# Will this change to a Trainium2 kernel pass its check?

The kernel runs 3 model parts in a row (ast, sdxl, stablelm) on the 8 cores of one Trainium2 chip. It is written with Tile and Bass and kept as a source tree under src/, which a build step joins into one file. The check builds it, runs it in the instruction-level simulator with the race detector on, and compares the outputs with a reference. The source before the change passes.

## The change

~~~diff
--- a/src/ast/attention.py
+++ b/src/ast/attention.py
@@ -29,7 +29,7 @@
     k.loaded(f"b_o{i}", nc.vector)
     m = k.dve.tick(nc.vector.tensor_tensor(p.xb[:, :WIDTH], p.x[:, :WIDTH], p.wide_of("b_o", i), op=ALU.add))
     tally, mark = p.got["mix"]
-    k.stream.window(20, (tally, mark))
+    k.stream.window(10, (tally, mark))
     tally.wait(nc.tensor, mark)
     return project(k, p, f"ast{i}_o", p.mix_in, CHUNKS, PIECES, k.arena.banks[0:2], m)
 
--- a/src/ast/layer.py
+++ b/src/ast/layer.py
@@ -4,7 +4,7 @@
 from src.common.attend import attend
 from src.common.consts import clear_qk, zero_row
 from src.common.dims import CORES, OWN
-def run(k, p, fillers, constants, sdxl):
+def run(k, p, fillers, constants, sdxl, after_share):
     nc = k.nc
     clear_qk(k, p.Q, p.K, p.V)
     loaded = k.loaded("x", nc.vector)
@@ -15,11 +15,11 @@
         x = p.x_in if i == 0 else p.x
         qkv(k, p, i, x, pieces, fillers.pop(0))
         p.ones = zero_row(k, p.Q)
-        attend(k, p, HEADS, window=60, filler=constants if i == 0 else None)
+        attend(k, p, HEADS, window=40, filler=constants if i == 0 else None)
         if i == 1:
             sdxl.load_wide(k, ("b_o",))
         pieces = out(k, p, i)
-        pieces = mlp(k, p, i, pieces, i == LAYERS - 1, fillers.pop(0))
+        pieces = mlp(k, p, i, pieces, i == LAYERS - 1, fillers.pop(0), *after_share if i == 1 else ())
     return pieces
 def gather(k, p, y0_all):
     k.dve.wait(k.nc.gpsimd, p.x_mark)
--- a/src/ast/mlp.py
+++ b/src/ast/mlp.py
@@ -1,7 +1,7 @@
 from src.ast.config import CHUNKS, EPS, OWN_BLOCKS, PIECES
 from src.common.dims import ALU, OWN
 from src.common.mlp import Mlp, Norm, biased, hidden, share
-def mlp(k, p, i, pieces, last, filler):
+def mlp(k, p, i, pieces, last, filler, after_share=lambda: None):
     cols = p.cols
     norm = Norm(CHUNKS, EPS, lambda c: cols.get(("g_m", i), c), lambda c: cols.get(("b_m", i), c), on_act=2, groups=(((0, 1), "pair"),))
     c = Mlp(
@@ -13,9 +13,10 @@
         wide=(f"b_down{i}", p.wide_of("b_down", i)),
         norm=norm,
         entry=lambda name, m: (f"ast{i}_up{m // CHUNKS}", m % CHUNKS, m % CHUNKS == CHUNKS - 1),
-        window=45,
+        window=40,
     )
     share(k, p, norm, p.x, pieces, filler)
+    after_share()
     xb_mark = biased(k, p, c)
     hidden(k, p, c)
     sibling(k, p, i)
@@ -48,7 +49,7 @@
         k.stream.release(f"ast{i}_down{j}", m)
     tally, mark = p.got["sum"]
     tally.wait(nc.tensor, mark)
-    k.stream.window(16, (tally, mark))
+    k.stream.window(8, (tally, mark))
     for (_, _, at, cols), bank in zip(PIECES, banks):
         part = slice(at, at + cols)
         ins = nc.tensor.matmul(bank.ap[:OWN, :cols], lhsT=k.ident[:OWN, :OWN], rhs=p.sums_in[:, part], start=False, stop=True)
--- a/src/common/arena.py
+++ b/src/common/arena.py
@@ -49,13 +49,13 @@
     q2=(21760, 3840),
     PTc=(39680, 3840),
     mix_tok=(27904, 2560),
-    hT_all=(6400, 15360),
-    sdxl_part=(21760, 15360),
+    hT_all=(6400, 7680),
+    sdxl_part=(21760, 7680),
     ast_hT=(39680, 2304),
     ast_hid=(41984, 4608),
     ast_part=(46592, 1536),
     ast_sums=(48128, 1536),
-    sums_in=(39680, 17920),
+    sums_in=(39680, 10240),
     hid=(57600, 7680),
     act0=(65280, 768),
     act1=(66048, 768),
--- a/src/main.py
+++ b/src/main.py
@@ -1,16 +1,17 @@
 from src.schedule import run
 ALL = ("core_a", "core_b", "hbm")
+DIE = ("core_b", "hbm")
 def input_shard_spec():
     return {
         "ast_x": (ALL, None),
         "ast_w_up": (None, None, "hbm"),
         "ast_b_up": (None, "hbm"),
         "ast_w_down": (None, "hbm", None),
-        "sdxl_w_down": (ALL, None),
-        "sdxl_w_gate": (None, ALL),
-        "sdxl_w_up": (None, ALL),
-        "sdxl_b_gate": (ALL,),
-        "sdxl_b_up": (ALL,),
+        "sdxl_w_down": (DIE, None),
+        "sdxl_w_gate": (None, DIE),
+        "sdxl_w_up": (None, DIE),
+        "sdxl_b_gate": (DIE,),
+        "sdxl_b_up": (DIE,),
         "sdxl_w_ck": (None, ALL),
         "sdxl_w_cv": (None, ALL),
         "stablelm_w_q": (None, ALL),
--- a/src/schedule.py
+++ b/src/schedule.py
@@ -22,7 +22,7 @@
     a = ast_plan.Plan(k)
     s = sdxl_plan.Plan(k, a)
     q = lm_plan.Plan(k, s)
-    with section(k, "ast", also=(y0_all,)):
+    with section(k, "ast"):
         k.stream.add(stream_order(k, a, s, q))
         k.stream.window(2)
         a.cols.load(nc.sync)
@@ -43,12 +43,10 @@
         def constants():
             s.cols.turn(k.arena.banks[5])
             lm_plan.constants(k, q, *k.arena.banks[4:6])
-        pieces = ast.run(k, a, [warm, warm, lambda: memory.turn(k, s), keys_values], constants, s)
-        ast.gather(k, a, y0_all)
-        memory.send(k, s)
+        pieces = ast.run(k, a, [warm, warm, lambda: memory.turn(k, s), keys_values], constants, s, [lambda: memory.send(k, s)])
         s.load_wide(k, ("b_co", "b_down"))
     with section(k, "sdxl_attention", apart=(y0_all,)):
-        pieces = sdxl.attention(k, s, a.y0, pieces, a.x_mark)
+        pieces = sdxl.attention(k, s, a.y0, pieces, a.x_mark, lambda: ast.gather(k, a, y0_all))
         hand_over(k, y0_all, "y0", ranks=(0,))
     store(tc, outs[0], y0_all)
     with section(k, "sdxl"):
--- a/src/sdxl/config.py
+++ b/src/sdxl/config.py
@@ -1,8 +1,7 @@
 from src.common.heads import Heads
 WIDTH = 1280
 CHUNKS = 10
-OWN_HIDDEN = 640
-OWN_BLOCKS = 5
+OWN_BLOCKS = 10
 MEM = 128
 MEM_CHUNKS = 16
 OWN_KV = 160
--- a/src/sdxl/layer.py
+++ b/src/sdxl/layer.py
@@ -6,11 +6,12 @@
 from src.sdxl.cross_attention import cross
 from src.sdxl.mlp import mlp
 from src.sdxl.self_attention import out, qkv
-def attention(k, p, y0, pieces, x_mark):
+def attention(k, p, y0, pieces, x_mark, gather):
     p.x_mark = x_mark
     qkv(k, p, y0, pieces)
     p.ones = zero_row(k, p.Q)
-    attend(k, p, HEADS, window=90)
+    gather()
+    attend(k, p, HEADS, window=52)
     memory.clear_q2(k, p)
     return out(k, p, y0)
 def rest(k, p, pieces):
--- a/src/sdxl/mlp.py
+++ b/src/sdxl/mlp.py
@@ -1,8 +1,8 @@
-from src.common.dims import ALU, CORES, OWN, P
+from src.common.dims import ALU, OWN, P
 from src.common.heads import token_runs
 from src.common.mlp import Mlp, Norm, biased, hidden, share
 from src.sdxl.config import CHUNKS, EPS, OWN_BLOCKS, PIECES
-ORDER = (3, 4, 5, 0, 1, 2)
+ORDER = (2, 1, 0)
 def mlp(k, p, pieces):
     cols = p.cols
     norm = Norm(
@@ -11,7 +11,7 @@
         lambda c: cols.get("g_m", c),
         lambda c: cols.get("b_m", c),
         on_act=3,
-        groups=(((0, 1), "pair"), ((2, 3), "die"), ((4, 5, 6, 7), "far")),
+        groups=(((0, 1), "pair"), ((2, 3), "die")),
         lands_on=("q", "k", "v", "mix", "memory"),
     )
     c = Mlp(
@@ -22,7 +22,7 @@
         bias=lambda name, m: cols.get(f"b_{name}", m),
         wide=("sdxl_b_down", p.wide_of("b_down")),
         norm=norm,
-        entry=lambda name, m: (f"sdxl_{name}", m, m == OWN_BLOCKS - 1),
+        entry=lambda name, m: (f"sdxl_{name}{m // 5}", m % 5, m % 5 == 4),
         window=60,
     )
     share(k, p, norm, p.x, pieces)
@@ -32,47 +32,49 @@
     return collect(k, p, xb_mark)
 def partial(k, p):
     nc, banks = k.nc, k.arena.banks
-    w = k.stream.use("sdxl_down")
     n = 0
     for tb in ORDER:
         for _, _, at, cols in PIECES:
             bank = banks[n % 6]
             bank.claim(nc.tensor)
             for m in range(OWN_BLOCKS):
+                w = k.stream.use(f"sdxl_down{m // 5}")
                 lhsT = p.hid[:, m, tb * P : (tb + 1) * P]
-                ins = nc.tensor.matmul(bank.ap[:, :cols], lhsT=lhsT, rhs=w[:, m, at : at + cols], start=m == 0, stop=m == OWN_BLOCKS - 1)
+                ins = nc.tensor.matmul(bank.ap[:, :cols], lhsT=lhsT, rhs=w[:, m % 5, at : at + cols], start=m == 0, stop=m == OWN_BLOCKS - 1)
             eng, tally = ((nc.vector, k.dve), (nc.scalar, k.act))[n % 2]
             k.pe.wait(eng, k.pe.tick(ins))
             dst, src = p.part[:, tb, at : at + cols], bank.ap[:, :cols]
             tally.tick(nc.vector.tensor_copy(dst, src) if tally is k.dve else nc.scalar.copy(dst, src))
             bank.give(tally)
             n += 1
-        for slot in range(1, CORES):
-            if (OWN * slot + OWN - 1) // P == tb:
+        for slot in (3, 2, 1):
+            if OWN * slot // P == tb:
                 for tally in (k.dve, k.act):
                     tally.wait(nc.gpsimd, tally.at)
                 send_slot(k, p, slot)
-    k.stream.release("sdxl_down")
+    for i in range(2):
+        k.stream.release(f"sdxl_down{i}")
 def send_slot(k, p, slot):
     runs = token_runs(0, at=OWN * slot)
     moves = [(p.part[q : q + n, chunk, :], p.sums_in[row : row + n, slot, :]) for row, n, chunk, q in runs]
-    k.exchange.send("sums", lambda me, to: moves, distances=(slot,), ends=lambda d: "sums_far" if d > 3 else "sums_near")
+    k.exchange.send("sums", lambda me, to: moves, distances=(slot,), ends=lambda d: f"sums{d}")
 def collect(k, p, xb_mark):
     nc, ex, out = k.nc, k.exchange, []
-    far, near = ex.got("sums_far", 4), ex.got("sums_near", 3)
+    got = {slot: ex.got(f"sums{slot}", 1) for slot in (3, 2, 1)}
     for tally in (k.dve, k.act):
         tally.wait(nc.tensor, tally.at)
     banks = k.arena.banks[0:4]
-    for first, slots, got in ((True, (4, 5, 6, 7), far), (False, (1, 2, 3), near)):
-        got[0].wait(nc.tensor, got[1])
+    for slot in (0, 3, 2, 1):
+        if slot:
+            tally, mark = got[slot]
+            tally.wait(nc.tensor, mark)
         for (_, _, at, cols), bank in zip(PIECES, banks):
             part = slice(at, at + cols)
-            if first:
+            if slot == 0:
                 bank.claim(nc.tensor)
-                nc.tensor.matmul(bank.ap[:OWN, :cols], lhsT=k.ident[:OWN, :OWN], rhs=p.part[:OWN, 0, part], start=True, stop=False)
-            for s in slots:
-                ins = nc.tensor.matmul(bank.ap[:OWN, :cols], lhsT=k.ident[:OWN, :OWN], rhs=p.sums_in[:, s, part], start=False, stop=s == 3)
-            if not first:
+            rhs = p.sums_in[:, slot, part] if slot else p.part[:OWN, 0, part]
+            ins = nc.tensor.matmul(bank.ap[:OWN, :cols], lhsT=k.ident[:OWN, :OWN], rhs=rhs, start=slot == 0, stop=slot == 1)
+            if slot == 1:
                 k.pe.wait(nc.vector, k.pe.tick(ins))
                 k.dve.wait(nc.vector, xb_mark)
                 m = k.dve.tick(nc.vector.tensor_tensor(p.y1[:, part], bank.ap[:OWN, :cols], p.xb[:, part], op=ALU.add))
--- a/src/sdxl/plan.py
+++ b/src/sdxl/plan.py
@@ -1,9 +1,9 @@
 from src.common.arena import KEPT, KEPT_PLAN, SHARED, SHARED_PLAN
 from src.common.consts import Columns
-from src.common.dims import BF16, CORES, F32, HEAD, OWN, P, TOKENS, UNIT
+from src.common.dims import BF16, F32, HEAD, OWN, P, UNIT
 from src.common.stream import Entry, HalfEntry, Side, rows
 from src.common.tally import Slot
-from src.sdxl.config import CHUNKS, HEADS, MEM, MEM_CHUNKS, OWN_BLOCKS, OWN_HIDDEN, OWN_KV, WIDTH
+from src.sdxl.config import CHUNKS, HEADS, MEM, MEM_CHUNKS, OWN_BLOCKS, OWN_KV, WIDTH
 COLUMN_KEYS = ("g_a", "b_a", "g_c", "b_c", "g_m", "b_m", "b_gate", "b_up")
 WIDE_KEYS = ("b_o", "b_co", "b_down")
 def halves(k, key):
@@ -15,9 +15,10 @@
     out = [HalfEntry(f"sdxl_{key}", k.ins[f"sdxl_w_{key}"], CHUNKS, HEADS) for key in ("k", "q", "v")]
     for key in ("o", "cq", "co"):
         out += halves(k, key)
-    for key in ("gate", "up"):
-        out.append(Entry(f"sdxl_{key}", rows(k.ins[f"sdxl_w_{key}"], 0, CHUNKS), CHUNKS, OWN_HIDDEN))
-    out.append(Entry("sdxl_down", rows(k.ins["sdxl_w_down"], 0, OWN_BLOCKS), OWN_BLOCKS, WIDTH))
+    for i in range(2):
+        for key in ("gate", "up"):
+            out.append(Entry(f"sdxl_{key}{i}", rows(k.ins[f"sdxl_w_{key}"], 0, CHUNKS, 640 * i, 640), CHUNKS, 640))
+    out += [Entry(f"sdxl_down{i}", rows(k.ins["sdxl_w_down"], 5 * i, 5), 5, WIDTH) for i in range(2)]
     return out
 class Plan:
     def __init__(self, k, ast):
@@ -47,11 +48,11 @@
         self.PTc = a.shared("PTc", [P, 2 * CHUNKS, OWN], BF16)
         self.mix_tok = a.shared("mix_tok", [OWN, 2 * CHUNKS, HEAD], BF16)
         self.rec = a.kept("stats", [OWN, 2 * CHUNKS], F32, tag="sdxl_rec")
-        self.hT_all = a.shared("hT_all", [P, CORES, CHUNKS, OWN], BF16)
+        self.hT_all = a.shared("hT_all", [P, 4, CHUNKS, OWN], BF16)
         self.acts = [Slot(a.shared(f"act{i}", [P, UNIT], BF16)[:]) for i in range(2)]
-        self.hid = a.shared("hid", [P, OWN_BLOCKS, TOKENS], BF16)
-        self.part = a.shared("sdxl_part", [P, 6, WIDTH], BF16)
-        self.sums_in = a.put("sums_in", [OWN, CORES, WIDTH], BF16, SHARED + SHARED_PLAN["sums_in"][0] - 2 * WIDTH)
+        self.hid = a.shared("hid", [P, OWN_BLOCKS, 4 * OWN], BF16)
+        self.part = a.shared("sdxl_part", [P, 3, WIDTH], BF16)
+        self.sums_in = a.shared("sums_in", [OWN, 4, WIDTH], BF16)
     def wide_of(self, key):
         return self.wide[:, WIDE_KEYS.index(key), :]
     def columns(self, k):
--- a/src/stablelm/heads.py
+++ b/src/stablelm/heads.py
@@ -17,37 +17,42 @@
     k.warm(24, banks[7])
     for tally, mark in p.got["lm_h"]:
         tally.wait(nc.tensor, mark)
-    n = 0
-    for name, out in (("k", p.K), ("q", p.Q)):
-        for b in range(2):
-            bank, spun, turned = banks[n % 2], banks[2 + n % 2], p.turned[n % 2]
-            raw = p.raw[name][:, b, :POSITIONS]
-            k.pe.wait(nc.scalar, project(k, p, name, bank, b))
-            m = k.act.tick(nc.scalar.activation(raw, bank.ap[:, :POSITIONS], ACTF.Identity, bias=p.cols.get(f"b_{name}", b)))
-            bank.give(k.act)
-            k.act.wait(nc.tensor, m)
-            k.act.wait(nc.gpsimd, m)
-            spun.claim(nc.tensor)
-            ins = nc.tensor.matmul(spun.ap[:, :POSITIONS], lhsT=p.tables[:, :P], rhs=raw, start=True, stop=True)
-            k.pe.wait(nc.vector, k.pe.tick(ins))
-            if n >= 2:
-                k.dve.wait(nc.gpsimd, p.sums[n - 2])
-            t = turned[:, :POSITIONS]
-            m = k.pool.tick(nc.gpsimd.tensor_tensor(t, raw, p.cos[:, :POSITIONS], op=ALU.mult))
-            s = p.spun[n % 2][:, :POSITIONS]
-            k.dve.wait(nc.vector, k.dve.tick(nc.vector.tensor_tensor(s, spun.ap[:, :POSITIONS], p.sin[:, :POSITIONS], op=ALU.mult)))
-            spun.give(k.dve)
-            k.pool.wait(nc.vector, m)
-            for side in range(2):
-                rows = slice(side * HEAD, (side + 1) * HEAD)
-                k.dve.tick(nc.vector.tensor_tensor(out[:HEAD, 2 * b + side, :POSITIONS], t[rows], s[rows], op=ALU.add))
-            p.sums.append(k.dve.at)
-            n += 1
-def values(k, p):
+    lag = None
+    for n, (name, b) in enumerate((name, b) for name in ("k", "q") for b in range(2)):
+        bank, raw = banks[n % 2], p.raw[name][:, b, :POSITIONS]
+        k.pe.wait(nc.scalar, project(k, p, name, bank, b))
+        m = k.act.tick(nc.scalar.activation(raw, bank.ap[:, :POSITIONS], ACTF.Identity, bias=p.cols.get(f"b_{name}", b)))
+        bank.give(k.act)
+        if lag:
+            rotate(k, p, *lag)
+        lag = (n, name, b, raw, m)
+    return lag
+def rotate(k, p, n, name, b, raw, ready):
+    nc, spun, turned = k.nc, k.arena.banks[2 + n % 2], p.turned[n % 2]
+    k.act.wait(nc.tensor, ready)
+    k.act.wait(nc.gpsimd, ready)
+    spun.claim(nc.tensor)
+    ins = nc.tensor.matmul(spun.ap[:, :POSITIONS], lhsT=p.tables[:, :P], rhs=raw, start=True, stop=True)
+    k.pe.wait(nc.vector, k.pe.tick(ins))
+    if n >= 2:
+        k.dve.wait(nc.gpsimd, p.sums[n - 2])
+    t = turned[:, :POSITIONS]
+    m = k.pool.tick(nc.gpsimd.tensor_tensor(t, raw, p.cos[:, :POSITIONS], op=ALU.mult))
+    s = p.spun[n % 2][:, :POSITIONS]
+    k.dve.wait(nc.vector, k.dve.tick(nc.vector.tensor_tensor(s, spun.ap[:, :POSITIONS], p.sin[:, :POSITIONS], op=ALU.mult)))
+    spun.give(k.dve)
+    k.pool.wait(nc.vector, m)
+    for side in range(2):
+        rows, out = slice(side * HEAD, (side + 1) * HEAD), (p.K if name == "k" else p.Q)
+        k.dve.tick(nc.vector.tensor_tensor(out[:HEAD, 2 * b + side, :POSITIONS], t[rows], s[rows], op=ALU.add))
+    p.sums.append(k.dve.at)
+def values(k, p, lag):
     nc, banks = k.nc, k.arena.banks
     for b in range(2):
         bank = banks[4 + b]
         k.pe.wait(nc.scalar, project(k, p, "v", bank, b))
+        if b == 0:
+            rotate(k, p, *lag)
         k.act.tick(nc.scalar.activation(p.vT[:, b, :POSITIONS], bank.ap[:, :POSITIONS], ACTF.Identity, bias=p.cols.get("b_v", b)))
         bank.give(k.act)
     k.act.wait(nc.tensor, k.act.at)
--- a/src/stablelm/layer.py
+++ b/src/stablelm/layer.py
@@ -18,8 +18,7 @@
     for eng in (nc.scalar, nc.vector):
         k.pool.wait(eng, k.pool.at)
     residual(k, p)
-    qk(k, p)
-    values(k, p)
+    values(k, p, qk(k, p))
 def rest(k, p):
     k.act.wait(k.nc.tensor, k.act.at)
     attention(k, p)
~~~

## Review

The diff shrinks hT_all, sdxl_part and sums_in in src/common/arena.py and moves sums_in in src/sdxl/plan.py from an explicit put to a.shared. This read of the arena follows from that hunk: which byte ranges do these tiles and their neighbours hold in the plan, and how do shared, kept and put place and order a tile?

~~~text
$ cat -n src/common/arena.py | sed -n '1,80p'
1	from src.common.dims import BANK, BF16, F32, P
2	from src.common.tally import Slot
3	RING = 91 * 1024
4	KEPT = RING
5	KEPT_PLAN = dict(
6	    ident=(0, 256),
7	    cols=(256, 1024),
8	    wide=(1280, 9216),
9	    x=(10496, 5120),
10	    xb=(15616, 5120),
11	    xn=(20736, 2560),
12	    hT=(23296, 1920),
13	    mix_in=(25216, 1920),
14	    stats=(27136, 192),
15	    small=(27328, 64),
16	    nm2=(27392, 64),
17	    nmb=(27456, 64),
18	    recs=(27520, 64),
19	    onehot=(27584, 1024),
20	    nmc=(28608, 64),
21	    nmcT=(28672, 1152),
22	    kvc=(29824, 832),
23	    lm_tables=(30656, 512),
24	    lm_cos=(31168, 672),
25	    lm_sin=(31840, 672),
26	    lm_masks=(32512, 512),
27	    idle=(33024, 1024),
28	)
29	KEPT_BYTES = 34048
30	SHARED = KEPT + KEPT_BYTES
31	SHARED_PLAN = dict(
32	    qT=(0, 1920),
33	    kT=(1920, 1920),
34	    v=(3840, 2560),
35	    Q=(6400, 3840),
36	    K=(10240, 4608),
37	    V=(14848, 3840),
38	    PT0=(18688, 4608),
39	    PT1=(23296, 4608),
40	    mixT=(27904, 2304),
41	    mixn0=(30208, 384),
42	    mixn1=(30592, 384),
43	    scratch=(30976, 2304),
44	    KTc=(33280, 2560),
45	    Vc=(35840, 3840),
46	    sdxl_hT=(57600, 3840),
47	    mem=(62208, 4096),
48	    memT=(51968, 4096),
49	    q2=(21760, 3840),
50	    PTc=(39680, 3840),
51	    mix_tok=(27904, 2560),
52	    hT_all=(6400, 15360),
53	    sdxl_part=(21760, 15360),
54	    ast_hT=(39680, 2304),
55	    ast_hid=(41984, 4608),
56	    ast_part=(46592, 1536),
57	    ast_sums=(48128, 1536),
58	    sums_in=(39680, 17920),
59	    hid=(57600, 7680),
60	    act0=(65280, 768),
61	    act1=(66048, 768),
62	    lm_hT=(0, 12288),
63	    lm_xres=(12288, 1536),
64	    lm_mix_all=(13824, 10240),
65	    lm_q=(24064, 1344),
66	    lm_k=(25408, 1344),
67	    lm_t0=(26752, 1344),
68	    lm_t1=(28096, 1344),
69	    lm_spun0=(29440, 1344),
70	    lm_spun1=(30784, 1344),
71	    lm_Q=(32128, 2688),
72	    lm_K=(34816, 2688),
73	    lm_PT0=(37504, 1920),
74	    lm_PT1=(39424, 1920),
75	    lm_V=(41344, 1600),
76	    lm_mix=(42944, 1536),
77	    lm_mixT=(44480, 1280),
78	    lm_vT=(45760, 1344),
79	    lm_x_odd=(47104, 2560),
80	    lm_y=(49664, 1536),
~~~

The plan puts sums_in at 39680 for 10240 bytes, over PTc and the ast tiles up to ast_sums, and hT_all at 6400 for 7680 bytes over Q and K. How shared, kept and put behave was not in those lines. This read goes on in src/common/arena.py: do the placing functions or banks order tiles that share bytes?

~~~text
$ cat -n src/common/arena.py | sed -n '80,159p'
80	    lm_y=(49664, 1536),
81	    lm_rows=(51200, 12288),
82	)
83	SHARED_BYTES = 66816
84	TOTAL = SHARED + SHARED_BYTES
85	class Arena:
86	    def __init__(self, nc):
87	        self.nc = nc
88	        base = nc.alloc_sbuf_tensor("arena", [P, TOTAL // 4], F32)
89	        self.start = nc.sbuf_base - TOTAL if nc.sbuf_base >= TOTAL else 0
90	        self.base = base
91	        self.placed = []
92	        self.ring = self.put("ring", [P, RING // 2], BF16, 0)
93	        self.psum = nc.alloc_psum_tensor("psum", [P, 8, BANK], F32)
94	        self.banks = [Slot(self.psum[:, i, :]) for i in range(8)]
95	    def put(self, name, shape, dtype, offset):
96	        t = self.nc.alloc_sbuf_tensor_at(name, list(shape), dtype, offset=self.start + offset)
97	        self.placed.append(t)
98	        return t
99	    def kept(self, name, shape, dtype, tag=None):
100	        off, size = KEPT_PLAN[name]
101	        return self._fit(tag or name, shape, dtype, KEPT + off, size)
102	    def shared(self, name, shape, dtype, tag=None):
103	        off, size = SHARED_PLAN[name]
104	        return self._fit(tag or name, shape, dtype, SHARED + off, size)
105	    def _fit(self, name, shape, dtype, offset, size):
106	        need = (2 if dtype == BF16 else 4)
107	        for n in shape[1:]:
108	            need *= n
109	        assert need <= size, (name, shape, need, size)
110	        return self.put(name, shape, dtype, offset)
~~~

Lines 95 to 110 of src/common/arena.py place each tile at a raw offset; kept and shared check its size alone, put checks nothing, and none of these lines names a wait. The imports of src/sdxl/mlp.py in the diff point to src/common/mlp.py: how do share and hidden use groups, lands_on, hT_all and hid, so that two arrival groups, without far, and 384 tokens still fit?

~~~text
$ cat -n src/common/mlp.py | sed -n '1,80p'
1	from src.common.dims import ACTF, ALU, OWN, P
2	from src.common.norm import layer_norm
3	class Norm:
4	    def __init__(self, chunks, eps, gain, shift, on_act, groups, lands_on=(), **layer_norm):
5	        self.chunks, self.eps, self.gain, self.shift, self.on_act = chunks, eps, gain, shift, on_act
6	        self.groups, self.lands_on, self.layer_norm = groups, lands_on, layer_norm
7	class Mlp:
8	    def __init__(self, layer, chunks, blocks, gated, bias, wide, norm, entry, window):
9	        self.layer, self.chunks, self.blocks, self.gated = layer, chunks, blocks, gated
10	        self.bias, self.wide, self.groups, self.norm, self.entry, self.window = bias, wide, norm.groups, norm, entry, window
11	        self.width = chunks * P
12	def share(k, p, c, x, pieces, filler=None, buffer=None, blocks=None):
13	    nc, ex = k.nc, k.exchange
14	    sources = [(x[:, a:z], tally, mark) for a, z, tally, mark in pieces]
15	    buffer = p.hT_all if buffer is None else buffer
16	    out, sent = buffer[:, 0], ex.sent(c.groups[-1][1])
17	    for eng in (nc.vector, nc.scalar):
18	        sent.wait(eng, sent.at)
19	        if p.h_pair_read:
20	            p.h_pair_read[0].wait(eng, p.h_pair_read[1])
21	    p.h_ready = layer_norm(k, x, sources, c.eps, blocks or c.chunks, c.gain, c.shift, k.arena.banks[6:8], c.on_act, out=out, filler=filler, **c.layer_norm)
22	    for tally, mark in p.h_ready:
23	        tally.wait(nc.gpsimd, mark)
24	    if c.lands_on:
25	        ex.drain(*c.lands_on)
26	    src = out.rearrange("p c n -> p (c n)")
27	    names = {s: name for slots, name in c.groups for s in slots if s}
28	    to_slot = lambda me, to: [(src, buffer[:, me ^ to].rearrange("p c n -> p (c n)"))]
29	    ex.send(c.groups[-1][1], to_slot, distances=list(names), ends=lambda d: names[d])
30	    for slots, name in c.groups:
31	        p.got[name] = ex.got(name, sum(1 for s in slots if s))
32	def biased(k, p, c):
33	    k.loaded(c.wide[0], k.nc.vector)
34	    return k.dve.tick(k.nc.vector.tensor_tensor(p.xb[:, : c.width], p.x[:, : c.width], c.wide[1], op=ALU.add))
35	def hidden(k, p, c):
36	    nc, banks = k.nc, k.arena.banks
37	    unit = 0
38	    k.warm(5, banks[5])
39	    names = ("gate", "up") if c.gated else ("up",)
40	    for tally, mark in p.h_ready:
41	        tally.wait(nc.tensor, mark)
42	    for slots, got in c.groups:
43	        tally, mark = p.got[got]
44	        tally.wait(nc.tensor, mark)
45	        if slots is c.groups[-1][0]:
46	            k.stream.window(c.window, (tally, mark))
47	        n = len(slots)
48	        cols = slice(slots[0] * OWN, (slots[-1] + 1) * OWN)
49	        for m in range(c.blocks):
50	            out = p.hid[:, m, cols]
51	            for i, name in enumerate(names):
52	                bank = banks[(len(names) * unit + i) % 6]
53	                entry, block, last = c.entry(name, m)
54	                w = k.stream.use(entry)
55	                bank.claim(nc.tensor)
56	                for j in range(c.chunks):
57	                    ins = nc.tensor.matmul(
58	                        bank.ap[:, : n * OWN].rearrange("p (r n) -> p r n", r=n),
59	                        lhsT=w[:, j, block * P : (block + 1) * P],
60	                        rhs=p.hT_all[:, slots[0] : slots[-1] + 1, j, :],
61	                        start=j == 0,
62	                        stop=j == c.chunks - 1,
63	                    )
64	                mark = k.pe.tick(ins)
65	                if last and slots is c.groups[-1][0]:
66	                    k.stream.release(entry, mark)
67	                bias, src = c.bias(name, m), bank.ap[:, : n * OWN]
68	                if i == 0:
69	                    act = p.acts[unit % 2] if c.gated else None
70	                    k.pe.wait(nc.scalar, mark)
71	                    if c.gated:
72	                        act.claim(nc.scalar)
73	                    a = k.act.tick(nc.scalar.activation(act.ap[:, : n * OWN] if c.gated else out, src, ACTF.Gelu_apprx_tanh, bias=bias))
74	                    bank.give(k.act)
75	                else:
76	                    k.pe.wait(nc.vector, mark)
77	                    k.act.wait(nc.vector, a)
78	                    k.dve.tick(nc.vector.scalar_tensor_tensor(out, src, bias, act.ap[:, : n * OWN], ALU.add, ALU.mult))
79	                    bank.give(k.dve)
80	                    act.give(k.dve)
~~~

Line 29 of src/common/mlp.py sends on the last group's name, which becomes die, and line 25 drains lands_on; line 67 takes a bias column for each of c.blocks, now 10. Columns is imported in the src/sdxl/plan.py hunk from src/common/consts.py. How does Columns size and place those larger gate and up biases?

~~~text
$ cat -n src/common/consts.py | sed -n '1,60p'
1	from src.common.dims import ACTF, ALU, BF16, F32, P
2	def identity(k):
3	    nc, ident = k.nc, k.ident
4	    m = k.pool.tick(nc.gpsimd.memset(ident[:], 1.0))
5	    k.pool.wait(nc.gpsimd, m)
6	    k.pool.tick(
7	        nc.gpsimd.affine_select(
8	            out=ident[:], in_=ident[:], pattern=[[1, P]], compare_op=ALU.is_equal, fill=0.0, base=0, channel_multiplier=-1
9	        )
10	    )
11	    k.ident_mark = k.pool.at
12	class Columns:
13	    def __init__(self, k, name, offset, parts, rows_at):
14	        self.k, self.name, self.parts, self.first = k, f"{name}_cols", parts, {}
15	        total, self.layer_cols = 0, {}
16	        for key, src in parts:
17	            n = src[0].shape[0] if isinstance(src, list) else src.shape[-1] // P
18	            self.first[key] = total
19	            self.layer_cols[key] = n // 2
20	            total += n
21	        assert total <= P
22	        self.total = total
23	        self.rows = k.arena.put(f"{name}_rows", [P, P], BF16, rows_at)
24	        self.cols = k.arena.put(f"{name}_cols", [P, total], F32, offset)
25	    def load(self, queue, keys=None):
26	        for key, src in self.parts:
27	            at = self.first[key]
28	            if keys is not None and key not in keys:
29	                continue
30	            if isinstance(src, list):
31	                self.k.side_by_half(self.name, [self.rows[at : at + src[0].shape[0], :]], [[s] for s in src], queue)
32	            else:
33	                n = src.shape[-1] // P
34	                self.k.side(self.name, self.rows[at : at + n, :], src.rearrange("(n p) -> n p", p=P), queue)
35	    def turn(self, bank):
36	        k, nc = self.k, self.k.nc
37	        k.loaded(self.name, nc.tensor)
38	        k.pool.wait(nc.tensor, k.ident_mark)
39	        bank.claim(nc.tensor)
40	        out = bank.ap.bitcast(BF16)[:, : self.total]
41	        m = k.pe.tick(nc.tensor.transpose(out, self.rows[: self.total, :], k.ident[: self.total, : self.total]))
42	        k.pe.wait(nc.vector, m)
43	        m = k.dve.tick(nc.vector.tensor_copy(self.cols[:], out))
44	        bank.give(k.dve)
45	        for eng in (nc.vector, nc.scalar):
46	            k.dve.wait(eng, m)
47	    def get(self, key, start=0, n=1):
48	        key, layer = key if key not in self.first else (key, 0)
49	        at = self.first[key] + layer * self.layer_cols[key] + start
50	        return self.cols[:, at : at + n]
51	def clear_qk(k, Q, K, V):
52	    nc = k.nc
53	    k.dve.tick(nc.vector.memset(Q[64:P], 0.0))
54	    k.dve.tick(nc.vector.memset(K[64:P], 0.0))
55	    k.dve.tick(nc.vector.memset(V[:, :, 64::66], 1.0))
56	    k.dve.wait(nc.scalar, k.dve.at)
57	    k.act.tick(nc.scalar.activation(K[64:65], K[64:65], ACTF.Copy, scale=0.0, bias=1.0))
58	def zero_row(k, Q):
59	    nc = k.nc
60	    k.pe.wait(nc.gpsimd, k.pe.at)
~~~

The same line in src/sdxl/plan.py imports Columns, so the counts that its users give matter beside the class itself. This search over src/ follows from that import and from the cols entry of 1024 bytes in src/common/arena.py line 7: where is each Columns object built, at what offset in which tile, and who turns or loads it?

~~~text
$ grep -rnE 'Columns|kept\("cols"|\.columns\(|cols\.(load|turn)|"nmc|scratch|def chunks|sdxl_cols' src
src/sdxl/plan.py:2:from src.common.consts import Columns
src/sdxl/plan.py:26:        self.cols = self.columns(k)
src/sdxl/plan.py:45:        self.nmc = a.kept("nmc", [OWN, 2 * CHUNKS], BF16)
src/sdxl/plan.py:46:        self.nmcT = a.kept("nmcT", [P, 3, 2 * OWN], BF16)
src/sdxl/plan.py:59:        return Columns(k, "sdxl", KEPT + KEPT_PLAN["cols"][0] + 480, parts, SHARED + SHARED_PLAN["scratch"][0] + 256)
src/schedule.py:28:        a.cols.load(nc.sync)
src/schedule.py:30:        s.cols.load(nc.sync)
src/schedule.py:31:        q.cols.load(nc.sync)
src/schedule.py:44:            s.cols.turn(k.arena.banks[5])
src/common/arena.py:43:    scratch=(30976, 2304),
src/common/consts.py:12:class Columns:
src/ast/layer.py:13:    p.cols.turn(k.arena.banks[0])
src/ast/plan.py:3:from src.common.consts import Columns
src/ast/plan.py:18:    return Columns(k, "ast", KEPT + KEPT_PLAN["cols"][0], parts, SHARED + SHARED_PLAN["scratch"][0])
src/stablelm/plan.py:3:from src.common.consts import Columns
src/stablelm/plan.py:25:        self.cols = self.columns(k)
src/stablelm/plan.py:47:        scratch = SHARED + SHARED_PLAN["scratch"][0] + 768
src/stablelm/plan.py:48:        self.angles = a.put("lm_angles", [P, 2, 3, ROTARY], BF16, scratch)
src/stablelm/plan.py:49:        self.anglesT = a.put("lm_anglesT", [32, 2, POSITIONS], BF16, scratch + 192)
src/stablelm/plan.py:52:        return Columns(k, "lm", KEPT + KEPT_PLAN["cols"][0] + 768, parts, SHARED + SHARED_PLAN["scratch"][0] + 512)
src/stablelm/plan.py:65:    p.cols.turn(bank_a)
~~~

src/sdxl/plan.py line 59 puts sdxl_cols at cols plus 480 and src/stablelm/plan.py line 52 puts lm_cols at cols plus 768, so 288 bytes lie between. Hazards to look into are column overlap, lost waits before receives, shared hid bytes, and counts on sums. This read follows from line 59: how many F32 columns do the parts give with doubled gate and up?

~~~text
$ cat -n src/sdxl/plan.py | sed -n '1,75p'
1	from src.common.arena import KEPT, KEPT_PLAN, SHARED, SHARED_PLAN
2	from src.common.consts import Columns
3	from src.common.dims import BF16, CORES, F32, HEAD, OWN, P, TOKENS, UNIT
4	from src.common.stream import Entry, HalfEntry, Side, rows
5	from src.common.tally import Slot
6	from src.sdxl.config import CHUNKS, HEADS, MEM, MEM_CHUNKS, OWN_BLOCKS, OWN_HIDDEN, OWN_KV, WIDTH
7	COLUMN_KEYS = ("g_a", "b_a", "g_c", "b_c", "g_m", "b_m", "b_gate", "b_up")
8	WIDE_KEYS = ("b_o", "b_co", "b_down")
9	def halves(k, key):
10	    w = k.ins[f"sdxl_w_{key}"]
11	    return [Entry(f"sdxl_{key}{i}", rows(w, 0, CHUNKS, 640 * i, 640), CHUNKS, 640) for i in range(2)]
12	def memory_weights(k):
13	    return [Entry(f"sdxl_{key}", rows(k.ins[f"sdxl_w_{key}"], 0, MEM_CHUNKS), MEM_CHUNKS, OWN_KV) for key in ("ck", "cv")]
14	def weights(k):
15	    out = [HalfEntry(f"sdxl_{key}", k.ins[f"sdxl_w_{key}"], CHUNKS, HEADS) for key in ("k", "q", "v")]
16	    for key in ("o", "cq", "co"):
17	        out += halves(k, key)
18	    for key in ("gate", "up"):
19	        out.append(Entry(f"sdxl_{key}", rows(k.ins[f"sdxl_w_{key}"], 0, CHUNKS), CHUNKS, OWN_HIDDEN))
20	    out.append(Entry("sdxl_down", rows(k.ins["sdxl_w_down"], 0, OWN_BLOCKS), OWN_BLOCKS, WIDTH))
21	    return out
22	class Plan:
23	    def __init__(self, k, ast):
24	        a = k.arena
25	        self.got = ast.got
26	        self.cols = self.columns(k)
27	        self.x = a.kept("x", [OWN, WIDTH], F32, tag="sdxl_x")
28	        self.xb = a.kept("xb", [OWN, WIDTH], F32, tag="sdxl_xb")
29	        self.y1 = a.kept("x", [OWN, WIDTH], BF16, tag="sdxl_y1")
30	        self.wide = a.kept("wide", [OWN, len(WIDE_KEYS), WIDTH], BF16, tag="sdxl_wide")
31	        self.h_pair, self.h_pair_read = a.shared("sdxl_hT", [P, 2, CHUNKS, OWN], BF16), None
32	        self.qT, self.kT = (a.shared(n, [P, CHUNKS // 2, 2 * OWN], BF16, tag=f"sdxl_{n}") for n in ("qT", "kT"))
33	        self.v = a.shared("v", [OWN, 2, WIDTH // 2], BF16, tag="sdxl_v")
34	        self.Q, self.K, self.V, self.PT, self.mixn, self.mix_in = ast.Q, ast.K, ast.V, ast.PT, ast.mixn, ast.mix_in
35	        self.maxima = ast.maxima
36	        self.mixT = a.shared("mixT", [P, 3 * UNIT], BF16, tag="sdxl_mixT")
37	        self.mem = a.shared("mem", [MEM, MEM_CHUNKS * P], BF16)
38	        self.memT = a.shared("memT", [P, MEM_CHUNKS, MEM], BF16)
39	        self.k_own = a.kept("kvc", [P, 2, MEM], BF16, tag="k_own")
40	        self.v_own = a.put("v_own", [MEM, OWN_KV], BF16, KEPT + KEPT_PLAN["kvc"][0] + 512)
41	        self.KTc = a.shared("KTc", [P, CHUNKS, MEM], BF16)
42	        self.Vc = a.shared("Vc", [MEM, 2 * CHUNKS, HEAD + 2], BF16)
43	        self.onehot = a.kept("onehot", [P, 4, P], BF16)
44	        self.q2 = a.shared("q2", [P, CHUNKS, 2, OWN], BF16)
45	        self.nmc = a.kept("nmc", [OWN, 2 * CHUNKS], BF16)
46	        self.nmcT = a.kept("nmcT", [P, 3, 2 * OWN], BF16)
47	        self.PTc = a.shared("PTc", [P, 2 * CHUNKS, OWN], BF16)
48	        self.mix_tok = a.shared("mix_tok", [OWN, 2 * CHUNKS, HEAD], BF16)
49	        self.rec = a.kept("stats", [OWN, 2 * CHUNKS], F32, tag="sdxl_rec")
50	        self.hT_all = a.shared("hT_all", [P, CORES, CHUNKS, OWN], BF16)
51	        self.acts = [Slot(a.shared(f"act{i}", [P, UNIT], BF16)[:]) for i in range(2)]
52	        self.hid = a.shared("hid", [P, OWN_BLOCKS, TOKENS], BF16)
53	        self.part = a.shared("sdxl_part", [P, 6, WIDTH], BF16)
54	        self.sums_in = a.put("sums_in", [OWN, CORES, WIDTH], BF16, SHARED + SHARED_PLAN["sums_in"][0] - 2 * WIDTH)
55	    def wide_of(self, key):
56	        return self.wide[:, WIDE_KEYS.index(key), :]
57	    def columns(self, k):
58	        parts = [(key, k.ins[f"sdxl_{key}"][:]) for key in COLUMN_KEYS]
59	        return Columns(k, "sdxl", KEPT + KEPT_PLAN["cols"][0] + 480, parts, SHARED + SHARED_PLAN["scratch"][0] + 256)
60	    def early_items(self, k):
61	        return [
62	            Side("mem", lambda: k.side("mem", self.mem[:], k.ins["sdxl_mem"][:, :]), 4096),
63	            *memory_weights(k),
64	        ]
65	    def load_wide(self, k, keys):
66	        k.dve.wait(k.nc.sync, k.dve.at)
67	        for key in keys:
68	            k.side(f"sdxl_{key}", self.wide_of(key), k.ins[f"sdxl_{key}"][:].partition_broadcast(OWN))
~~~

The same comparison needs the other tile at cols plus 768, which src/stablelm/plan.py line 52 places, and the code at line 65 that turns it. This search over src/stablelm follows from those lines: which keys make up lm_cols and in what order, and where is each key read?

~~~text
$ grep -rnE 'cols|parts|COLUMN_KEYS|def constants' src/stablelm
src/stablelm/inputs.py:7:    nc, ex, cols = k.nc, k.exchange, p.cols
src/stablelm/inputs.py:18:        lambda c: cols.get("g_a", c),
src/stablelm/inputs.py:19:        lambda c: cols.get("b_a", c),
src/stablelm/inputs.py:24:        cols=slice(1, 96, 2),
src/stablelm/plan.py:8:COLUMN_KEYS = ("g_a", "b_a", "b_q", "b_k", "b_v")
src/stablelm/plan.py:25:        self.cols = self.columns(k)
src/stablelm/plan.py:51:        parts = [(key, k.ins[f"stablelm_{key}"][:]) for key in COLUMN_KEYS]
src/stablelm/plan.py:52:        return Columns(k, "lm", KEPT + KEPT_PLAN["cols"][0] + 768, parts, SHARED + SHARED_PLAN["scratch"][0] + 512)
src/stablelm/plan.py:63:def constants(k, p, bank_a, bank_b):
src/stablelm/plan.py:65:    p.cols.turn(bank_a)
src/stablelm/heads.py:26:            m = k.act.tick(nc.scalar.activation(raw, bank.ap[:, :POSITIONS], ACTF.Identity, bias=p.cols.get(f"b_{name}", b)))
src/stablelm/heads.py:51:        k.act.tick(nc.scalar.activation(p.vT[:, b, :POSITIONS], bank.ap[:, :POSITIONS], ACTF.Identity, bias=p.cols.get("b_v", b)))
~~~

COLUMN_KEYS gives six keys of 10 columns and two of 5, 70 in all or 280 bytes; with gate and up at 10 each it is 80, or 320 bytes, past the 288 up to lm_cols, whose first key is g_a. This search follows from alloc_sbuf_tensor_at in the arena: does the library or simulator reject overlap, or report reads of bytes that another tensor overwrote?

~~~text
$ grep -rnE 'alloc_sbuf_tensor_at|[Ss]tale|uninit|unwritten|another tensor|poison|last_writer|overlap' lib/concourse
(library or docs, not printed)
~~~

The diff moves the layer share from far to die and splits the arrivals of the sums into sums1 to sums3, and these exchanges use send with ends, got, sent and drain. This search over src/ follows from line 29 of src/common/mlp.py and send_slot in the diff: where are those exchange functions defined, and which sends use each name?

~~~text
$ grep -rnE 'def (send|got|sent|drain|section|window|release|use|run)\b|(exchange|ex)\.(send|got|sent|drain)\(|"far"|"die"|sums_|OWN_HIDDEN|lands_on=' src
src/sdxl/self_attention.py:34:    ex.sent("y0").wait(nc.vector, ex.sent("y0").at)
src/sdxl/config.py:4:OWN_HIDDEN = 640
src/sdxl/layer.py:20:    k.exchange.send("y1", lambda me, to: [(p.y1[:, :], y1_all[me * OWN : (me + 1) * OWN, :])] if to == 0 else [])
src/sdxl/layer.py:21:    k.exchange.got("y1", CORES)
src/sdxl/mlp.py:14:        groups=(((0, 1), "pair"), ((2, 3), "die"), ((4, 5, 6, 7), "far")),
src/sdxl/mlp.py:15:        lands_on=("q", "k", "v", "mix", "memory"),
src/sdxl/mlp.py:58:    moves = [(p.part[q : q + n, chunk, :], p.sums_in[row : row + n, slot, :]) for row, n, chunk, q in runs]
src/sdxl/mlp.py:59:    k.exchange.send("sums", lambda me, to: moves, distances=(slot,), ends=lambda d: "sums_far" if d > 3 else "sums_near")
src/sdxl/mlp.py:62:    far, near = ex.got("sums_far", 4), ex.got("sums_near", 3)
src/sdxl/mlp.py:74:                ins = nc.tensor.matmul(bank.ap[:OWN, :cols], lhsT=k.ident[:OWN, :OWN], rhs=p.sums_in[:, s, part], start=False, stop=s == 3)
src/sdxl/plan.py:6:from src.sdxl.config import CHUNKS, HEADS, MEM, MEM_CHUNKS, OWN_BLOCKS, OWN_HIDDEN, OWN_KV, WIDTH
src/sdxl/plan.py:19:        out.append(Entry(f"sdxl_{key}", rows(k.ins[f"sdxl_w_{key}"], 0, CHUNKS), CHUNKS, OWN_HIDDEN))
src/sdxl/plan.py:54:        self.sums_in = a.put("sums_in", [OWN, CORES, WIDTH], BF16, SHARED + SHARED_PLAN["sums_in"][0] - 2 * WIDTH)
src/sdxl/memory.py:18:    nc, banks, sums = k.nc, k.arena.banks, k.exchange.sent("sums")
src/sdxl/memory.py:61:def send(k, p):
src/sdxl/memory.py:63:    k.exchange.send("memory", lambda me, to: key_moves(p, me) + value_moves(p, me))
src/sdxl/memory.py:64:    p.got["memory"] = k.exchange.got("memory", 8)
src/sdxl/cross_attention.py:110:    k.exchange.sent("mix").wait(nc.vector, k.exchange.sent("mix").at)
src/schedule.py:16:def run(tc, ins, outs):
src/schedule.py:65:        k.exchange.drain()
src/common/section.py:6:def section(k, name, apart=(), also=()):
src/common/arena.py:58:    sums_in=(39680, 17920),
src/common/stream.py:34:    def use(self, name, eng=None):
src/common/stream.py:42:    def release(self, name, mark=None):
src/common/stream.py:44:    def window(self, kilobytes, *after):
src/common/mlp.py:4:    def __init__(self, chunks, eps, gain, shift, on_act, groups, lands_on=(), **layer_norm):
src/common/mlp.py:16:    out, sent = buffer[:, 0], ex.sent(c.groups[-1][1])
src/common/mlp.py:25:        ex.drain(*c.lands_on)
src/common/mlp.py:29:    ex.send(c.groups[-1][1], to_slot, distances=list(names), ends=lambda d: names[d])
src/common/mlp.py:31:        p.got[name] = ex.got(name, sum(1 for s in slots if s))
src/common/exchange.py:14:    def sent(self, name):
src/common/exchange.py:18:    def send(self, name, plan, distances=range(CORES), ends=None):
src/common/exchange.py:60:    def got(self, name, senders):
src/common/exchange.py:62:    def drain(self, *names):
src/common/attend.py:10:        ex.send("mix", mix_plan(heads, u, p.mixT, p.mix_in))
src/common/attend.py:12:    ex.sent("mix").wait(nc.scalar, ex.sent("mix").at)
src/common/attend.py:17:    p.got["mix"] = ex.got("mix", 8 * heads.slots)
src/common/attend.py:28:    def run(self, ready_qk, ready_v, after_unit):
src/common/qkv.py:15:        k.exchange.send(name, plan)
src/common/qkv.py:16:        p.got[name] = k.exchange.got(name, 8)
(58 lines in all)
~~~

The library lines printed named no check of one tensor's read against another's write, but the list was cut at 40 of 224. The uses of send, got and drain point to src/common/exchange.py. This search first follows from the arena's alloc_sbuf_tensor_at: what do the simulator stubs and Bass say on aliasing and on a read of replaced bytes?

~~~text
$ grep -rnE 'def alloc_sbuf_tensor_at|clobber|tenant|[Aa]lias(es|ed|ing) .*(tensor|SBUF|tile)|uninitiali[sz]ed|never written|overwritten|reads? .*(another|other|different) (tensor|tile)|(StaleRead|BadRead|UninitRead)' lib/concourse
(library or docs, not printed)
~~~

The search answered in part: bass_interp_rust.pyi lines 453 to 465 have a read check, on by default, described as raising for unwritten bytes or those of another tensor. That points to the outcome of an overlap of sdxl_cols and lm_cols. This read around those lines follows: what exactly does the check treat as another tensor's bytes, and is any tile exempt?

~~~text
$ cat -n lib/concourse/bass_interp_rust.pyi | sed -n '440,500p'
(library or docs, not printed)
~~~

By default the check refuses a read of bytes that another tensor, or none, wrote last, and no exemption is shown beyond turning the check off. The order hazards of the moved memory.send and ast.gather, and the renamed sums and die channels, stay open. This read follows from the search hits in src/common/exchange.py: which semaphores does send take, who waits, and what does drain hold back?

~~~text
$ cat -n src/common/exchange.py | sed -n '1,75p'
1	from concourse import bass
2	from src.common.chip import ARMS, ENGINES, FAR, NEAR, place_of, rank_of
3	from src.common.dims import CORES
4	from src.common.tally import Tally
5	PORTS = 32
6	class Exchange:
7	    def __init__(self, k):
8	        self.k, self.nc = k, k.nc
9	        self.arrivals, self.departures = {}, {}
10	    def arrived(self, name):
11	        if name not in self.arrivals:
12	            self.arrivals[name] = Tally(self.k.tc, f"arrived_{name}")
13	        return self.arrivals[name]
14	    def sent(self, name):
15	        if name not in self.departures:
16	            self.departures[name] = Tally(self.k.tc, f"sent_{name}")
17	        return self.departures[name]
18	    def send(self, name, plan, distances=range(CORES), ends=None):
19	        ends = ends or (lambda d: name)
20	        for d in distances:
21	            self.arrived(ends(d))
22	        counts, idle = set(), []
23	        for arm in self.nc.gpsimd.switch_core_id(n=ARMS):
24	            me = rank_of(arm)
25	            transfers = []
26	            for mask, group in ((NEAR, range(0, 4)), (FAR, range(4, 8))):
27	                pieces = []
28	                for d in group:
29	                    if d not in distances:
30	                        continue
31	                    moves = plan(me, me ^ d)
32	                    end = dict(write_sem=self.arrived(ends(d)).sem, **place_of(arm, me ^ d))
33	                    moves = [m for src, dst in moves for m in cut(src, dst)]
34	                    if mask == FAR:
35	                        moves = moves[len(moves) // 2 :] + moves[: len(moves) // 2]
36	                    pieces += [([src], [bass.Dst(dst, **end)]) for src, dst in moves]
37	                if pieces:
38	                    transfers.append(bass.RemoteDMATransfer(dma_engine_mask=mask, pieces=pieces))
39	            if transfers:
40	                self.nc.gpsimd.remote_dma_fused(transfers, local_sem=self.sent(name).sem)
41	                counts.add(ENGINES * len(transfers))
42	            else:
43	                idle.append(rank_of(arm))
44	        assert len(counts) == 1, (name, counts)
45	        if idle:
46	            for arm in self.nc.gpsimd.switch_core_id(n=ARMS):
47	                if rank_of(arm) in idle:
48	                    self.nc.gpsimd.sem_inc(self.sent(name).sem, max(counts))
49	        self.sent(name).expect(counts.pop())
50	    def spread(self, name, src, slot):
51	        near = lambda d: name if d < 2 else f"{name}{d}"
52	        self.send(name, lambda me, to: [(src, slot(me))], distances=(0, 1, 2, 4, 6), ends=near)
53	        marks = [self.got(name, 2)]
54	        for d in (2, 4, 6):
55	            tally, mark = self.got(f"{name}{d}", 1)
56	            marks.append((tally, mark))
57	            tally.wait(self.nc.gpsimd, mark)
58	            self.send(f"{name}_on", lambda me, to, d=d: [(slot(me ^ d), slot(me ^ d))], distances=(1,))
59	        return marks + [self.got(f"{name}_on", 3)]
60	    def got(self, name, senders):
61	        return self.arrived(name), self.arrived(name).expect(ENGINES * senders)
62	    def drain(self, *names):
63	        for name, tally in self.departures.items():
64	            if not names or name in names:
65	                tally.wait(self.nc.gpsimd, tally.at)
66	def cut(src, dst):
67	    side = dst if "SB" in str(dst.space) else src
68	    first, n = side.start_partition(), side.shape[0]
69	    edges = [0] + [e for e in range(1, n) if (first + e) % PORTS == 0] + [n]
70	    return [(src[a:z], dst[a:z]) for a, z in zip(edges, edges[1:])]
~~~

The exchange lines answered the question in part: each end name has its own arrival tally, send counts departures under its name, and drain waits on GpSimd for departures. That supports separate sums1 to sums3 but leaves the moved memory.send and ast.gather unproved. What does the check report for the sdxl_cols bytes that lm_cols also covers?

## Verdict

1. The change shards the SDXL hidden layer over DIE, four cores instead of eight, so OWN_BLOCKS goes from 5 to 10 and b_gate and b_up give 10 columns each per core.
2. Columns (src/common/consts.py:15-24) takes the count from the input shape and asserts only total <= P. Before, six keys of 10 plus two of 5 made 70 F32 columns, 280 bytes. Now it is 80, 320 bytes.
3. sdxl_cols starts at cols+480 (src/sdxl/plan.py:59), lm_cols at cols+768 (src/stablelm/plan.py:52). The room is 288 bytes. Arena.put places without an overlap check, so columns 72 to 79, b_up 2 to 9, share bytes with lm_cols columns 0 to 7, from g_a.
4. In constants (src/schedule.py:44-45) s.cols.turn precedes lm_plan.constants, which turns lm_cols (src/stablelm/plan.py:65). Both copies run on Vector, and turn makes Vector wait for its copy (src/common/consts.py:45-46), so the later one replaces those bytes in order, without a race.
5. hidden reads b_up on Vector (src/common/mlp.py:67,78) at m = 2. ShadowMemory (bass_interp_rust.pyi:461-463) by default refuses a read of bytes that another tensor wrote last, so the outcome is a bad read rather than wrong values.
6. hT_all and hid fit their sizes by arithmetic (7680 bytes each); sums1 to sums3 have separate arrivals (src/common/exchange.py:10-13).
7. Still open: earlier memory.send, the moved ast.gather, section without y0_all, smaller windows, lagged rotate, reuse under sums_in. They weigh less, being unproved.

Forecast: bad read.

## The check

~~~text
tile_stack_ast_sdxl_stablelm.py: 37 modules, 2105 lines
E   concourse.bass_interp.WorkerFailure: Worker process crashed during simulation: 1 (exit code 1), 2 (exit code 1), 3 (exit code 1), 4 (exit code 1), 7 (exit code 1), 8 (exit code 1)
E   Worker 1 raised RuntimeError: Attempt to read data for sbuf tensor timed_kernel/sdxl_cols_128 (id: 41) accessed memory that's potentially conflicting with
E     - timed_kernel/lm_cols_158 (debug: Some(OpDebugInfo(OpDebugInfoData { op_name: None, tensorizer_id: None, filename: Some("tile_stack_ast_sdxl_stablelm.py"), lineno: Some(220), bass_funcname: Some("common_arena__Arena.put"), kernel_name: Some("test_tile_stack_ast_sdxl_stablelm:timed_kernel"), 
E    [len(self.mem_ids) = 101]
E   caused by RuntimeError: in instruction I-24051: OpDebugInfo(OpDebugInfoData { op_name: None, tensorizer_id: None, filename: Some("tile_stack_ast_sdxl_stablelm.py"), lineno: Some(728), bass_funcname: Some("common_mlp__hidden"), kernel_name: Some("test_tile_stack_ast_sdxl_stablelm:timed_kernel"), 
E   (The other workers' errors are in this exception's `raised`, and on stderr.)
1 failed
~~~

## Finding the cause

The check confirmed the overlap: a read of sdxl_cols in hidden met bytes of lm_cols. The cols slot holds 1024 bytes, so, with sdxl_cols left where it is, lm_cols clears it from 800 on and has to end by 1024. This read follows from src/stablelm/plan.py line 52: what chunk counts do g_a, b_a, b_q, b_k and b_v have?

~~~text
$ cat -n src/stablelm/plan.py | sed -n '1,80p'
1	import numpy as np
2	from src.common.arena import KEPT, KEPT_PLAN, SHARED, SHARED_PLAN
3	from src.common.consts import Columns
4	from src.common.dims import ALU, BF16, CORES, F32, HEAD, P
5	from src.common.stream import Entry, rows
6	from src.common.tally import Slot, Tally
7	from src.stablelm.config import CHUNKS, HEADS, NEVER, OWN, OWN_COLS, PADDED, POSITIONS, ROTARY, WIDTH, Y_WIDTH
8	COLUMN_KEYS = ("g_a", "b_a", "b_q", "b_k", "b_v")
9	def weights(k):
10	    return [Entry(f"lm_{key}", rows(k.ins[f"stablelm_w_{key}"], 0, CHUNKS), CHUNKS, OWN_COLS) for key in ("k", "q", "v", "o")]
11	def tables():
12	    t = np.zeros((P, 2 * P), np.float32)
13	    for m in range(P):
14	        e = m % HEAD
15	        if e < ROTARY:
16	            t[m + ROTARY, m] = -1.0
17	        elif e < 2 * ROTARY:
18	            t[m - ROTARY, m] = 1.0
19	        t[e % ROTARY if e < 2 * ROTARY else ROTARY, P + m] = 1.0
20	    return t
21	class Plan:
22	    def __init__(self, k, sdxl):
23	        a = k.arena
24	        self.got, self.y1 = sdxl.got, sdxl.y1
25	        self.cols = self.columns(k)
26	        self.tables = a.kept("lm_tables", [P, 2 * P], BF16)
27	        self.cos, self.sin = a.kept("lm_cos", [P, PADDED], BF16), a.kept("lm_sin", [P, PADDED], BF16)
28	        self.masks = a.kept("lm_masks", [P, 2, P], BF16)
29	        self.hT = a.kept("hT", [P, CHUNKS, OWN], BF16, tag="lm_hT_own")
30	        self.hT_all = a.shared("lm_hT", [P, CORES, CHUNKS, OWN], BF16)
31	        self.mix_all = a.shared("lm_mix_all", [P, CORES, 2, POSITIONS], BF16)
32	        self.xres = a.shared("lm_xres", [P, 3, OWN_COLS], BF16)
33	        self.raw = {n: a.shared(f"lm_{n}", [P, 2, PADDED], BF16) for n in ("q", "k")}
34	        self.turned = [a.shared(f"lm_t{i}", [P, PADDED], F32) for i in range(2)]
35	        self.spun = [a.shared(f"lm_spun{i}", [P, PADDED], F32) for i in range(2)]
36	        self.Q, self.K = (a.shared(n, [P, HEADS, PADDED], BF16) for n in ("lm_Q", "lm_K"))
37	        self.vT = a.shared("lm_vT", [P, 2, PADDED], BF16)
38	        self.V = a.shared("lm_V", [P, 3, HEADS, HEAD + 2], BF16)
39	        self.mix = a.shared("lm_mix", [P, 3, HEADS, HEAD], BF16)
40	        self.PT = [Slot(a.shared(f"lm_PT{i}", [P, 3, POSITIONS], BF16)[:]) for i in range(2)]
41	        self.mixT = a.shared("lm_mixT", [P, 2, POSITIONS], BF16)
42	        self.x_odd = a.shared("lm_x_odd", [OWN, Y_WIDTH], BF16)
43	        self.y = a.shared("lm_y", [P, 3, OWN_COLS], BF16)
44	        self.nmb, self.recs = a.kept("nmb", [P, 4, 4], BF16, tag="lm_nmb"), sdxl.maxima[2]
45	        at = SHARED + SHARED_PLAN["lm_rows"][0]
46	        self.rows = [a.put(f"lm_rows{t}", [P, WIDTH], BF16, at + 2 * WIDTH * t) for t in range(3)]
47	        scratch = SHARED + SHARED_PLAN["scratch"][0] + 768
48	        self.angles = a.put("lm_angles", [P, 2, 3, ROTARY], BF16, scratch)
49	        self.anglesT = a.put("lm_anglesT", [32, 2, POSITIONS], BF16, scratch + 192)
50	    def columns(self, k):
51	        parts = [(key, k.ins[f"stablelm_{key}"][:]) for key in COLUMN_KEYS]
52	        return Columns(k, "lm", KEPT + KEPT_PLAN["cols"][0] + 768, parts, SHARED + SHARED_PLAN["scratch"][0] + 512)
53	    def load_angles(self, k):
54	        queue = k.nc.sync
55	        for i, key in enumerate(("cos", "sin")):
56	            src = k.ins[f"stablelm_{key}"]
57	            k.side("lm_angles", self.angles[:, i, 0:2, :], src[0 : 2 * P, :].rearrange("(c p) f -> p c f", p=P), queue)
58	            k.side("lm_angles", self.angles[: POSITIONS - 2 * P, i, 2, :], src[2 * P :, :], queue)
59	    def load_table(self, k):
60	        table = k.nc.inline_tensor(tables(), name="lm_table")
61	        k.loads["lm_table"] = Tally(k.tc, "load_lm_table")
62	        k.loads["lm_table"].tick(k.nc.gpsimd.dma_start(out=self.tables[:], in_=table[:]), 16)
63	def constants(k, p, bank_a, bank_b):
64	    nc, pool = k.nc, nc_pool(k)
65	    p.cols.turn(bank_a)
66	    k.loaded("lm_angles", nc.tensor)
67	    k.loaded("lm_table", nc.tensor)
68	    for i in range(2):
69	        bank = bank_b
70	        bank.claim(nc.tensor)
71	        out = bank.ap.bitcast(BF16)
72	        for c in range(3):
73	            n = min(P, POSITIONS - c * P)
74	            ins = nc.tensor.transpose(out[:ROTARY, c * P : c * P + n], p.angles[:n, i, c, :], k.ident[:n, :n])
75	        k.pe.wait(nc.vector, k.pe.tick(ins))
76	        if i == 0:
77	            m = k.dve.tick(nc.vector.memset(p.anglesT[:], 1.0))
78	            k.dve.wait(nc.vector, m)
79	        m = k.dve.tick(nc.vector.tensor_copy(p.anglesT[:ROTARY, i, :], out[:ROTARY, :POSITIONS]))
80	        bank.give(k.dve)
~~~

This search follows from the same line 52 and from the KEPT_PLAN entry of cols: what are the stablelm chunk constants, and does another place use the cols offset?

~~~text
$ grep -rnE '^(WIDTH|CHUNKS|OWN_[A-Z]+|PIECES|HEADS|POSITIONS) *=|KEPT_PLAN\["cols"\]' src
src/sdxl/config.py:2:WIDTH = 1280
src/sdxl/config.py:3:CHUNKS = 10
src/sdxl/config.py:4:OWN_BLOCKS = 10
src/sdxl/config.py:7:OWN_KV = 160
src/sdxl/config.py:9:HEADS = Heads(full=2, runs=(((0, 8), (16, 2)), ((8, 8), (18, 2))))
src/sdxl/config.py:10:PIECES = tuple((str(i // 2), 320 * (i % 2), 320 * i, 320) for i in range(4))
src/sdxl/plan.py:60:        return Columns(k, "sdxl", KEPT + KEPT_PLAN["cols"][0] + 480, parts, SHARED + SHARED_PLAN["scratch"][0] + 256)
src/ast/config.py:3:WIDTH = 768
src/ast/config.py:4:CHUNKS = 6
src/ast/config.py:5:OWN_BLOCKS = 12
src/ast/config.py:6:PIECES = (("", 0, 0, 384), ("", 384, 384, 384))
src/ast/config.py:8:HEADS = Heads(full=1, runs=(((0, 4), (10, 2)), ((4, 4), (8, 2))))
src/ast/plan.py:18:    return Columns(k, "ast", KEPT + KEPT_PLAN["cols"][0], parts, SHARED + SHARED_PLAN["scratch"][0])
src/stablelm/config.py:1:WIDTH = 2048
src/stablelm/config.py:2:CHUNKS = 16
src/stablelm/config.py:3:POSITIONS = 320
src/stablelm/config.py:7:OWN_COLS = 256
src/stablelm/config.py:8:HEADS = 4
src/stablelm/plan.py:52:        return Columns(k, "lm", KEPT + KEPT_PLAN["cols"][0] + 768, parts, SHARED + SHARED_PLAN["scratch"][0] + 512)
~~~

The check output printed worker 1's error alone and said that the other workers' errors are in the exception's `raised` and on stderr. This search follows from that output: do the workers that raised name the same pair of tiles, or does any message name another tile, a race or a deadlock?

~~~text
$ grep -rnE '(raised|Error:|potentially conflicting|RaceCondition|SemaphoreRace|uninitialized|timed_kernel/[a-z_A-Z0-9]+ \()' check.log
18:RuntimeError: in instruction I-24051: OpDebugInfo(OpDebugInfoData { op_name: None, tensorizer_id: None, filename: Some("tile_stack_ast_sdxl_stablelm.py"), lineno: Some(728), bass_funcname: Some("common_mlp__hidden"), kernel_name: Some("test_tile_stack_ast_sdxl_stablelm:timed_kernel
34:RuntimeError: Attempt to read data for sbuf tensor timed_kernel/sdxl_cols_128 (id: 41) accessed memory that's potentially conflicting with
38:RuntimeError: in instruction I-24051: OpDebugInfo(OpDebugInfoData { op_name: None, tensorizer_id: None, filename: Some("tile_stack_ast_sdxl_stablelm.py"), lineno: Some(728), bass_funcname: Some("common_mlp__hidden"), kernel_name: Some("test_tile_stack_ast_sdxl_stablelm:timed_kernel
54:RuntimeError: Attempt to read data for sbuf tensor timed_kernel/sdxl_cols_128 (id: 41) accessed memory that's potentially conflicting with
58:RuntimeError: in instruction I-24051: OpDebugInfo(OpDebugInfoData { op_name: None, tensorizer_id: None, filename: Some("tile_stack_ast_sdxl_stablelm.py"), lineno: Some(728), bass_funcname: Some("common_mlp__hidden"), kernel_name: Some("test_tile_stack_ast_sdxl_stablelm:timed_kernel
74:RuntimeError: Attempt to read data for sbuf tensor timed_kernel/sdxl_cols_128 (id: 41) accessed memory that's potentially conflicting with
78:RuntimeError: in instruction I-24051: OpDebugInfo(OpDebugInfoData { op_name: None, tensorizer_id: None, filename: Some("tile_stack_ast_sdxl_stablelm.py"), lineno: Some(728), bass_funcname: Some("common_mlp__hidden"), kernel_name: Some("test_tile_stack_ast_sdxl_stablelm:timed_kernel
94:RuntimeError: Attempt to read data for sbuf tensor timed_kernel/sdxl_cols_128 (id: 41) accessed memory that's potentially conflicting with
98:RuntimeError: in instruction I-24051: OpDebugInfo(OpDebugInfoData { op_name: None, tensorizer_id: None, filename: Some("tile_stack_ast_sdxl_stablelm.py"), lineno: Some(728), bass_funcname: Some("common_mlp__hidden"), kernel_name: Some("test_tile_stack_ast_sdxl_stablelm:timed_kernel
114:RuntimeError: Attempt to read data for sbuf tensor timed_kernel/sdxl_cols_128 (id: 41) accessed memory that's potentially conflicting with
118:RuntimeError: in instruction I-24051: OpDebugInfo(OpDebugInfoData { op_name: None, tensorizer_id: None, filename: Some("tile_stack_ast_sdxl_stablelm.py"), lineno: Some(728), bass_funcname: Some("common_mlp__hidden"), kernel_name: Some("test_tile_stack_ast_sdxl_stablelm:timed_kerne
134:RuntimeError: Attempt to read data for sbuf tensor timed_kernel/sdxl_cols_128 (id: 41) accessed memory that's potentially conflicting with
151:E   Worker 1 raised RuntimeError: Attempt to read data for sbuf tensor timed_kernel/sdxl_cols_128 (id: 41) accessed memory that's potentially conflicting with
[cut]
~~~

All crash messages in check.log name sdxl_cols and lm_cols. CHUNKS is 16 in the stablelm config, so g_a and b_a take 16 columns each if unsplit. This search follows from COLUMN_KEYS in src/stablelm/plan.py: are b_q, b_k and b_v split over all cores, at 256 of 2048 each, so that lm_cols needs 38 columns?

~~~text
$ grep -rnE 'stablelm_(b_|g_)|sdxl_b_|^DIE|^ALL' src/main.py
2:ALL = ("core_a", "core_b", "hbm")
3:DIE = ("core_b", "hbm")
13:        "sdxl_b_gate": (DIE,),
14:        "sdxl_b_up": (DIE,),
21:        "stablelm_b_q": (ALL,),
22:        "stablelm_b_k": (ALL,),
23:        "stablelm_b_v": (ALL,),
~~~

The spec lines 21 to 23 of src/main.py shard b_q, b_k and b_v over ALL, so each likely gives 2 columns, matching the two blocks that heads.py reads. With 16 for g_a and b_a that makes 38 columns, 152 bytes, and 800 plus 152 is 952, within 1024. Does moving lm_cols to 800 clear the conflict?

The message names a read of sdxl_cols in hidden that met bytes of lm_cols. The DIE lines of src/main.py (13 and 14) double the per-core b_gate and b_up, so Columns counts 80 F32 columns, six keys of 10 plus two of 10, instead of 70. sdxl_cols begins at offset 480 of cols and needs 320 bytes, up to 800, but lm_cols begins at 768 (src/stablelm/plan.py line 52). The constants filler turns sdxl_cols first and lm_cols after it, so columns 72 to 79 of sdxl_cols, b_up 2 to 9, are replaced before hidden reads them. lm_cols needs likely 38 columns, 152 bytes, so a start at 800 ends at 952, within the 1024 bytes of cols.

~~~diff
--- a/src/stablelm/plan.py
+++ b/src/stablelm/plan.py
@@ -49,7 +49,7 @@
         self.anglesT = a.put("lm_anglesT", [32, 2, POSITIONS], BF16, scratch + 192)
     def columns(self, k):
         parts = [(key, k.ins[f"stablelm_{key}"][:]) for key in COLUMN_KEYS]
-        return Columns(k, "lm", KEPT + KEPT_PLAN["cols"][0] + 768, parts, SHARED + SHARED_PLAN["scratch"][0] + 512)
+        return Columns(k, "lm", KEPT + KEPT_PLAN["cols"][0] + 800, parts, SHARED + SHARED_PLAN["scratch"][0] + 512)
     def load_angles(self, k):
         queue = k.nc.sync
         for i, key in enumerate(("cos", "sin")):
~~~

The conflict between sdxl_cols and lm_cols will be gone, and the kernel will likely pass. A later fault from the moved memory.send, the moved ast.gather or the lagged rotate remains possible, because the first run stopped in hidden before it could exercise all of those parts.

~~~text
tile_stack_ast_sdxl_stablelm.py: 37 modules, 2105 lines
E   concourse.bass_interp.WorkerRaceCondition: Worker process crashed during simulation: 1 (exit code 1), 2 (exit code 1), 3 (exit code 1)
E   Worker 1 raised bass_rust.RaceCondition: Multi-core race on timed_kernel/lm_hT_164: prior op issued by core 0, current op issued by core 4 (detected on core 0)
E   WRITE(timed_kernel/lm_hT_164) without proper synchronization with prior op READ(timed_kernel/hT_all_151) that updates sent_die to 8, but this WRITE only waited on sent_die >= 0. The prior op reads the source of core 0's remote-DMA group 29 and is complete once directions 1 to 9 of the group's 12 have arrived (directions are numbered from 0, transfer by transfer: first the read_sems of a transfer's sources on other cores, then the write_sems of its destinations; a group in which some transfer has neither has one more direction, which never arrives): 9 of them arrived; core 2 semaphore 153: arrival value 8, this WRITE is ordered after 0; core 2 semaphore 153: arrival value 8, this WRITE is ordered after 0; core 2 semaphore 153: arrival value 8, this WRITE is ordered after 0; core 2 semaphore 153: arrival value 8, this WRITE is ordered after 0; core 1 semaphore 134: arrival value 24, this WRITE is ordered after 16; core 1 semaphore 134: arrival value 24, this WRITE is ordered after 16; core 1 semaphore 134: arrival value 24, this WRITE is ordered after 16; core 3 semaphore 153: arri
E   Prior Instruction I-23689 :  PL RemoteDMAHostgenTriggerAnt out=[dt.bfloat16@timed_kernel/hT_all_151_set+960:[[3840, 32], [1, 960]], dt.bfloat16@timed_kernel/hT_all_151_set+123840:[[3840, 32], [1, 960]], dt.bfloat16@timed_kernel/hT_all_151_set+246720:[[3840, 32], [1, 960]], dt.bfloat16@timed_kernel/hT_all_151_set+369600:[[3840, 32], [1, 960]], dt.bfloat16@timed_kernel/hT_all_151_set+1920:[[3840, 32], [1, 960]], dt.bfloat16@timed_kernel/hT_all_151_set+124800:[[3840, 32], [1, 960]], dt.bfloat16@timed_kernel/hT_all_151_set+247680:[[3840, 32], [1, 960]], dt.bfloat16@timed_kernel/hT_all_151_set+370560:[[3840, 32], [1, 960]], dt.bfloat16@timed_kernel/hT_all_151_set+2880:[[3840, 32], [1, 960]], dt.bfloat16@timed_kernel/hT_all_151_set+125760:[[3840, 32], [1, 960]], dt.bfloat16@timed_kernel/hT_all_151_set+248640:[[3840, 32], [1, 960]], dt.bfloat16@timed_kernel/hT_all_151_set+371520:[[3840, 32], [1, 960]]] in=[dt.bfloat16@timed_kernel/hT_all_151_set:[[3840, 32], [1, 960]], dt.bfloat16@timed_kernel/hT_all_151_set+122880:[[3840, 32], [1, 960]], dt.bfloat16@timed_kernel/hT_all_151_set+245760:[
E   Current Instruction I-25727 :  PL RemoteDMAHostgenTriggerAnt out=[dt.bfloat16@timed_kernel/lm_hT_164_set+3072:[[6144, 32], [1, 768]], dt.bfloat16@timed_kernel/lm_hT_164_set+199680:[[6144, 32], [1, 768]], dt.bfloat16@timed_kernel/lm_hT_164_set+396288:[[6144, 32], [1, 768]], dt.bfloat16@timed_kernel/lm_hT_164_set+592896:[[6144, 32], [1, 768]], dt.bfloat16@timed_kernel/lm_hT_164_set+3072:[[6144, 32], [1, 768]], dt.bfloat16@timed_kernel/lm_hT_164_set+199680:[[6144, 32], [1, 768]], dt.bfloat16@timed_kernel/lm_hT_164_set+396288:[[6144, 32], [1, 768]], dt.bfloat16@timed_kernel/lm_hT_164_set+592896:[[6144, 32], [1, 768]], dt.bfloat16@timed_kernel/lm_hT_164_set+3072:[[6144, 32], [1, 768]], dt.bfloat16@timed_kernel/lm_hT_164_set+199680:[[6144, 32], [1, 768]], dt.bfloat16@timed_kernel/lm_hT_164_set+396288:[[6144, 32], [1, 768]], dt.bfloat16@timed_kernel/lm_hT_164_set+592896:[[6144, 32], [1, 768]], dt.bfloat16@timed_kernel/lm_hT_164_set+396288:[[6144, 32], [1, 768]], dt.bfloat16@timed_kernel/lm_hT_164_set+592896:[[6144, 32], [1, 768]], dt.bfloat16@timed_kernel/lm_hT_164_set+3072:[[6144, 32],
E   Prior READ AP: PhysicalAccessPattern(ap=[[3840, 32], [1, 960]], offset=122880, dtype=dt.bfloat16, dynamic_ap_info=None, memref='timed_kernel/hT_all_151', memsetref='timed_kernel/hT_all_151_set', shape_register=None, bass_ap=None)
E   Current WRITE AP: PhysicalAccessPattern(ap=[[6144, 32], [1, 768]], offset=199680, dtype=dt.bfloat16, dynamic_ap_info=None, memref='timed_kernel/lm_hT_164', memsetref='timed_kernel/lm_hT_164_set', shape_register=None, bass_ap=None)
E   Shadow view of prior READ:2157
E   Shadow view of current WRITE:2404
E   Prior Instruction Traceback:
E     File "test_sim_stack_ast_sdxl_stablelm.py", line 1161, in test_tile_stack_ast_sdxl_stablelm
E       _rtest()
E     File "test_sim_stack_ast_sdxl_stablelm.py", line 867, in test_tile_stack_ast_sdxl_stablelm
E       _ret = tile_stack_ast_sdxl_stablelm_kernel(tc, ins, outs)
E     File "src/main.py:26, in tile_stack_ast_sdxl_stablelm_kernel
E       schedule__run(tc, ins, outs)
E     File "src/schedule.py:53, in schedule__run
E       pieces = sdxl_layer__rest(k, s, pieces)
E     File "src/sdxl/layer.py:18, in sdxl_layer__rest
E       return sdxl_mlp__mlp(k, p, sdxl_cross_attention__cross(k, p, pieces))
E     File "src/sdxl/mlp.py:28, in sdxl_mlp__mlp
E       common_mlp__share(k, p, norm, p.x, pieces)
E     File "src/common/mlp.py:29, in common_mlp__share
E       ex.send(c.groups[-1][1], to_slot, distances=list(names), ends=lambda d: names[d])
E     File "src/common/exchange.py:40, in send
E       self.nc.gpsimd.remote_dma_fused(transfers, local_sem=self.sent(name).sem)
E     File "concourse/bass.py", line 778, in checked
E   Current Instruction Traceback:
E     File "test_sim_stack_ast_sdxl_stablelm.py", line 1161, in test_tile_stack_ast_sdxl_stablelm
E       _rtest()
E     File "test_sim_stack_ast_sdxl_stablelm.py", line 867, in test_tile_stack_ast_sdxl_stablelm
E       _ret = tile_stack_ast_sdxl_stablelm_kernel(tc, ins, outs)
E     File "src/main.py:26, in tile_stack_ast_sdxl_stablelm_kernel
E       schedule__run(tc, ins, outs)
E     File "src/schedule.py:55, in schedule__run
E       stablelm_layer__heads(k, q, pieces)
E     File "src/stablelm/layer.py:11, in stablelm_layer__heads
E       stablelm_inputs__share(k, p, pieces)
E     File "src/stablelm/inputs.py:30, in stablelm_inputs__share
...
E       self.nc.gpsimd.remote_dma_fused(transfers, local_sem=self.sent(name).sem)
E     File "concourse/bass.py", line 778, in checked
E   (The other workers' errors are in this exception's `raised`, and on stderr.)
1 failed
~~~

The columns conflict is gone; the run now ends in a RaceCondition: core 4 writes lm_hT on core 0 without being ordered after core 0's read of hT_all for its die send. The trace names src/stablelm/inputs.py line 30. This read follows: what does share in that file wait for before its sends, and which distances do they reach?

~~~text
$ cat -n src/stablelm/inputs.py | sed -n '1,60p'
1	from src.common.dims import P
2	from src.common.heads import token_runs
3	from src.common.norm import layer_norm
4	from src.stablelm.config import EPS, OWN, OWN_COLS, SENDERS, Y_WIDTH, positions
5	STATS = ((0, 320), (320, 640), (640, 768), (768, 960), (960, 1280))
6	def share(k, p, pieces):
7	    nc, ex, cols = k.nc, k.exchange, p.cols
8	    sources = []
9	    for a, z in STATS:
10	        tally, mark = [(t, m) for first, end, t, m in pieces if first < z][-1]
11	        sources.append((p.y1[:, a:z], tally, mark))
12	    ready = layer_norm(
13	        k,
14	        p.y1,
15	        sources,
16	        EPS,
17	        Y_WIDTH // P,
18	        lambda c: cols.get("g_a", c),
19	        lambda c: cols.get("b_a", c),
20	        k.arena.banks[6:8],
21	        on_act=3,
22	        targets=lambda b: [b, b + 10] if b < 6 else [b],
23	        out=p.hT,
24	        cols=slice(1, 96, 2),
25	        again=3,
26	    )
27	    for tally, mark in ready:
28	        tally.wait(nc.gpsimd, mark)
29	    src = p.hT[:].rearrange("p c n -> p (c n)")
30	    p.got["lm_h"] = ex.spread("lm_h", src, lambda r: p.hT_all[:, r].rearrange("p c n -> p (c n)"))
31	    k.stream.window(40, *p.got["lm_h"])
32	def residual(k, p):
33	    nc, ex = k.nc, k.exchange
34	    pick = k.ident[: 2 * OWN, 1 : 2 * OWN : 2]
35	    for bank, at, n in zip(k.arena.banks[0:3], (0, 512, 1024), (512, 512, 256)):
36	        bank.claim(nc.tensor)
37	        ins = nc.tensor.matmul(bank.ap[:OWN, :n], lhsT=pick, rhs=p.y1[:, at : at + n], start=True, stop=True)
38	        k.pe.wait(nc.scalar, k.pe.tick(ins))
39	        k.act.tick(nc.scalar.copy(p.x_odd[:, at : at + n], bank.ap[:OWN, :n]))
40	        bank.give(k.act)
41	    k.act.wait(nc.gpsimd, k.act.at)
42	    def plan(me, to):
43	        n, col = positions(me), OWN_COLS * to % Y_WIDTH
44	        src = p.x_odd[:, col : col + OWN_COLS]
45	        return [(src[row : row + c], p.xres[q : q + c, chunk, :]) for row, c, chunk, q in token_runs(me, count=n, at=OWN * me)]
46	    ex.send("lm_x", plan)
47	    p.got["lm_x"] = ex.got("lm_x", SENDERS)
~~~

The same trace passes through src/stablelm/layer.py line 11 and src/schedule.py lines 53 to 55, on which the order of the SDXL sums exchange and the later share rests. This read follows from those lines: what runs between the sums of the SDXL layer and the share of StableLM, and does any exchange there cross the two dies?

~~~text
$ cat -n src/schedule.py | sed -n '16,72p'
16	def run(tc, ins, outs):
17	    nc = tc.nc
18	    k = Core(tc, ins, outs)
19	    k.norm = NormBuffers(k)
20	    y0_all = nc.dram_tensor("y0_all", [TOKENS, 768], BF16)
21	    y1_all = nc.dram_tensor("y1_all", [TOKENS, 1280], BF16)
22	    a = ast_plan.Plan(k)
23	    s = sdxl_plan.Plan(k, a)
24	    q = lm_plan.Plan(k, s)
25	    with section(k, "ast"):
26	        k.stream.add(stream_order(k, a, s, q))
27	        k.stream.window(2)
28	        a.cols.load(nc.sync)
29	        k.stream.window(16)
30	        s.cols.load(nc.sync)
31	        q.cols.load(nc.sync)
32	        q.load_angles(k)
33	        q.load_table(k)
34	        k.start_warm()
35	        identity(k)
36	        k.norm.start(k)
37	        memory.constants(k, s)
38	        def keys_values():
39	            memory.keys(k, s)
40	            memory.values(k, s)
41	        def warm():
42	            k.warm(8, k.arena.banks[5])
43	        def constants():
44	            s.cols.turn(k.arena.banks[5])
45	            lm_plan.constants(k, q, *k.arena.banks[4:6])
46	        pieces = ast.run(k, a, [warm, warm, lambda: memory.turn(k, s), keys_values], constants, s, [lambda: memory.send(k, s)])
47	        s.load_wide(k, ("b_co", "b_down"))
48	    with section(k, "sdxl_attention", apart=(y0_all,)):
49	        pieces = sdxl.attention(k, s, a.y0, pieces, a.x_mark, lambda: ast.gather(k, a, y0_all))
50	        hand_over(k, y0_all, "y0", ranks=(0,))
51	    store(tc, outs[0], y0_all)
52	    with section(k, "sdxl"):
53	        pieces = sdxl.rest(k, s, pieces)
54	    with section(k, "lm_heads", apart=(y1_all,)):
55	        lm.heads(k, q, pieces)
56	        sdxl.gather(k, s, y1_all)
57	        hand_over(k, y1_all, "y1", ranks=(0,))
58	    store(tc, outs[1], y1_all)
59	    with section(k, "lm_attention", apart=q.rows):
60	        lm.rest(k, q)
61	        for t in range(3):
62	            hand_over(k, q.rows[t], f"lm_y{t}", ranks=(0,))
63	        k.exchange.drain()
64	    for (first, n), rows in zip(BLOCKS, q.rows):
65	        store(tc, outs[2][first : first + n, :], rows)
66	    print("loads outside the windows:", k.stream.late)
67	def stream_order(k, a, s, q):
68	    items, early = a.items(k), s.early_items(k)
69	    def before(name, new):
70	        at = [e.name for e in items].index(name)
71	        items[at:at] = new
72	    before("ast1_k", early[:1])
~~~

The trace also names src/sdxl/layer.py line 18 before the sums, and src/sdxl/mlp.py holds send_slot and collect in their changed form. This read follows from the diff of src/sdxl/mlp.py: what is the present order of the share, the drains, the sums sends and the collect, where a barrier across the dies could stand?

~~~text
$ cat -n src/sdxl/mlp.py | sed -n '1,80p'
1	from src.common.dims import ALU, OWN, P
2	from src.common.heads import token_runs
3	from src.common.mlp import Mlp, Norm, biased, hidden, share
4	from src.sdxl.config import CHUNKS, EPS, OWN_BLOCKS, PIECES
5	ORDER = (2, 1, 0)
6	def mlp(k, p, pieces):
7	    cols = p.cols
8	    norm = Norm(
9	        CHUNKS,
10	        EPS,
11	        lambda c: cols.get("g_m", c),
12	        lambda c: cols.get("b_m", c),
13	        on_act=3,
14	        groups=(((0, 1), "pair"), ((2, 3), "die")),
15	        lands_on=("q", "k", "v", "mix", "memory"),
16	    )
17	    c = Mlp(
18	        "sdxl",
19	        CHUNKS,
20	        OWN_BLOCKS,
21	        gated=True,
22	        bias=lambda name, m: cols.get(f"b_{name}", m),
23	        wide=("sdxl_b_down", p.wide_of("b_down")),
24	        norm=norm,
25	        entry=lambda name, m: (f"sdxl_{name}{m // 5}", m % 5, m % 5 == 4),
26	        window=60,
27	    )
28	    share(k, p, norm, p.x, pieces)
29	    xb_mark = biased(k, p, c)
30	    hidden(k, p, c)
31	    partial(k, p)
32	    return collect(k, p, xb_mark)
33	def partial(k, p):
34	    nc, banks = k.nc, k.arena.banks
35	    n = 0
36	    for tb in ORDER:
37	        for _, _, at, cols in PIECES:
38	            bank = banks[n % 6]
39	            bank.claim(nc.tensor)
40	            for m in range(OWN_BLOCKS):
41	                w = k.stream.use(f"sdxl_down{m // 5}")
42	                lhsT = p.hid[:, m, tb * P : (tb + 1) * P]
43	                ins = nc.tensor.matmul(bank.ap[:, :cols], lhsT=lhsT, rhs=w[:, m % 5, at : at + cols], start=m == 0, stop=m == OWN_BLOCKS - 1)
44	            eng, tally = ((nc.vector, k.dve), (nc.scalar, k.act))[n % 2]
45	            k.pe.wait(eng, k.pe.tick(ins))
46	            dst, src = p.part[:, tb, at : at + cols], bank.ap[:, :cols]
47	            tally.tick(nc.vector.tensor_copy(dst, src) if tally is k.dve else nc.scalar.copy(dst, src))
48	            bank.give(tally)
49	            n += 1
50	        for slot in (3, 2, 1):
51	            if OWN * slot // P == tb:
52	                for tally in (k.dve, k.act):
53	                    tally.wait(nc.gpsimd, tally.at)
54	                send_slot(k, p, slot)
55	    for i in range(2):
56	        k.stream.release(f"sdxl_down{i}")
57	def send_slot(k, p, slot):
58	    runs = token_runs(0, at=OWN * slot)
59	    moves = [(p.part[q : q + n, chunk, :], p.sums_in[row : row + n, slot, :]) for row, n, chunk, q in runs]
60	    k.exchange.send("sums", lambda me, to: moves, distances=(slot,), ends=lambda d: f"sums{d}")
61	def collect(k, p, xb_mark):
62	    nc, ex, out = k.nc, k.exchange, []
63	    got = {slot: ex.got(f"sums{slot}", 1) for slot in (3, 2, 1)}
64	    for tally in (k.dve, k.act):
65	        tally.wait(nc.tensor, tally.at)
66	    banks = k.arena.banks[0:4]
67	    for slot in (0, 3, 2, 1):
68	        if slot:
69	            tally, mark = got[slot]
70	            tally.wait(nc.tensor, mark)
71	        for (_, _, at, cols), bank in zip(PIECES, banks):
72	            part = slice(at, at + cols)
73	            if slot == 0:
74	                bank.claim(nc.tensor)
75	            rhs = p.sums_in[:, slot, part] if slot else p.part[:OWN, 0, part]
76	            ins = nc.tensor.matmul(bank.ap[:OWN, :cols], lhsT=k.ident[:OWN, :OWN], rhs=rhs, start=slot == 0, stop=slot == 1)
77	            if slot == 1:
78	                k.pe.wait(nc.vector, k.pe.tick(ins))
79	                k.dve.wait(nc.vector, xb_mark)
80	                m = k.dve.tick(nc.vector.tensor_tensor(p.y1[:, part], bank.ap[:OWN, :cols], p.xb[:, part], op=ALU.add))
~~~

No exchange across the dies stands between the sums, now of distance 1 to 3, and the lm_h sends of distance 4 and 6. In the arena lm_hT spans 0 to 12288 and hT_all 6400 to 14080, while 14080 to 21760 no longer belongs to hT_all. This search follows from those plan entries: which SDXL code still uses Q, K, V, PT, qT, kT or v after self-attention?

~~~text
$ grep -rnE 'p\.(qT|kT|v|Q|K|V|PT|hT_all|h_pair)\b|\.wait\(nc\.gpsimd|send\(' src/sdxl
src/sdxl/self_attention.py:19:    share(k, p, norm, y0, pieces, lambda: k.warm(8, k.arena.banks[5]), buffer=p.h_pair, blocks=WRAP // 128)
src/sdxl/layer.py:12:    p.ones = zero_row(k, p.Q)
src/sdxl/layer.py:21:    k.exchange.send("y1", lambda me, to: [(p.y1[:, :], y1_all[me * OWN : (me + 1) * OWN, :])] if to == 0 else [])
src/sdxl/mlp.py:53:                    tally.wait(nc.gpsimd, tally.at)
src/sdxl/mlp.py:60:    k.exchange.send("sums", lambda me, to: moves, distances=(slot,), ends=lambda d: f"sums{d}")
src/sdxl/memory.py:6:        k.pool.wait(nc.gpsimd, k.pool.at)
src/sdxl/memory.py:13:    k.pe.wait(nc.gpsimd, k.pe.at)
src/sdxl/memory.py:15:        k.pool.wait(nc.gpsimd, k.pool.at)
src/sdxl/memory.py:61:def send(k, p):
src/sdxl/memory.py:63:    k.exchange.send("memory", lambda me, to: key_moves(p, me) + value_moves(p, me))
~~~

The candidate place, 14080 to 21760, holds the end of K, V and most of PT0 during self-attention, so their last readers must be ordered before a die mate writes hT_all there. This read follows from attend in src/sdxl/layer.py of the diff: where does attend send mix, and does it expect arrivals from all cores after their units have read V and PT?

~~~text
$ cat -n src/common/attend.py | sed -n '1,75p'
1	from src.common.dims import ACTF, ALU, AXIS, BF16, HEAD, P, SCALE, UNIT
2	from src.common.heads import mix_plan
3	V_COLS = HEAD + 2
4	def attend(k, p, heads, window, filler=None):
5	    ex, nc = k.exchange, k.nc
6	    att = Attention(k, heads, p)
7	    k.stream.window(window, p.got["v"])
8	    def after_unit(u):
9	        k.act.wait(nc.gpsimd, k.act.at)
10	        ex.send("mix", mix_plan(heads, u, p.mixT, p.mix_in))
11	    ready_qk = [p.got["k"], p.got["q"], (k.pool, p.ones), (k.act, k.act.at)]
12	    ex.sent("mix").wait(nc.scalar, ex.sent("mix").at)
13	    if filler:
14	        filler()
15	    k.warm(10, k.arena.banks[7])
16	    att.run(ready_qk, [p.got["v"]], after_unit)
17	    p.got["mix"] = ex.got("mix", 8 * heads.slots)
18	    nc.scalar.preload_act_table(ACTF.Gelu_apprx_tanh)
19	    k.warm(8, k.arena.banks[5])
20	class Attention:
21	    def __init__(self, k, heads, p):
22	        self.k, self.h = k, heads
23	        self.Q, self.K, self.V, self.mixT, self.PT, self.mixn = p.Q, p.K, p.V, p.mixT, p.PT, p.mixn
24	        b = k.arena.banks
25	        self.s_banks, self.t_banks, self.a_bank, self.r_bank = b[0:2], [b[2:4], b[4:6]], b[6], b[7]
26	        self.nm2, self.nmb, self.recs = p.maxima
27	        self.row_marks, self.t_marks, self.norm_marks = {}, {}, {}
28	    def run(self, ready_qk, ready_v, after_unit):
29	        nc = self.k.nc
30	        self.ready_v, self.after_unit = ready_v, after_unit
31	        for tally, mark in ready_qk:
32	            tally.wait(nc.tensor, mark)
33	        last = len(self.h.units) - 1
34	        steps = [(u, tb, half) for u in range(last + 1) for tb in range(3) for half in range(2)]
35	        def scores(n, warm=0):
36	            for s in steps[:n]:
37	                self.score(*s)
38	                self.k.warm(warm, self.a_bank)
39	            del steps[:n]
40	        scores(6, warm=1)
41	        self.row(0)
42	        scores(2)
43	        lag = None
44	        for u in range(last + 1):
45	            for j in range(3):
46	                self.probs(u, j)
47	                scores(1 if (u, j) > (0, 0) else 3)
48	                if lag is not None:
49	                    self.values(*lag)
50	                lag = (u, j)
51	                if j == 1 and u > 0:
52	                    self.turn(u - 1)
53	                if j == 1 and u < last:
54	                    self.row(u + 1)
55	                scores(1)
56	        self.values(*lag)
57	        self.turn(last)
58	    def score(self, u, tb, half):
59	        k, nc = self.k, self.k.nc
60	        slot, q0, _ = self.h.units[u]
61	        bank = self.s_banks[half]
62	        bank.claim(nc.tensor)
63	        q = self.Q[:, q0 + tb * P : q0 + (tb + 1) * P]
64	        m = k.pe.tick(nc.tensor.matmul(bank.ap[:, :UNIT], lhsT=q, rhs=self.K[:, slot, half * UNIT : (half + 1) * UNIT], start=True, stop=True))
65	        k.pe.wait(nc.vector, m)
66	        k.dve.tick(nc.vector.tensor_reduce(self.nm2[:, u % 2, tb, half : half + 1], bank.ap[:, :UNIT], axis=AXIS.X, op=ALU.max, negate=True))
67	        bank.give(k.dve)
68	        if (tb, half) == (2, 1):
69	            k.dve.wait(nc.vector, k.dve.at)
70	            if u >= 2:
71	                k.pe.wait(nc.vector, self.row_marks[u - 2][0])
72	            nm = self.nm2[:, u % 2]
73	            k.dve.tick(nc.vector.tensor_tensor(self.nmb[:, u % 2, 0:3], nm[:, :, 0], nm[:, :, 1], op=ALU.min))
74	            self.row_marks[u] = [None, k.dve.at]
75	    def row(self, u):
~~~

Lines 8 to 17 of src/common/attend.py send mix in after_unit and expect arrivals from 8 senders per slot, while no SDXL line in the last search names V or PT after attention. So 14080 to 21760 likely holds no tile then, and it avoids lm_hT. Does moving hT_all there end the race?

The RaceCondition names lm_hT, written by core 4 into core 0, against core 0's die send that reads hT_all. The change cut the share groups and send_slot in src/sdxl/mlp.py to distances 1 to 3, so core 4 no longer receives sums from core 0. Spread in src/common/exchange.py still sends lm_h at distances 4 and 6 directly. Before, sums arrived from seven other cores and likely ordered those writes after the reads of hT_all. In src/common/arena.py lm_hT is 0 to 12288 and hT_all 6400 to 14080, so slots 4 and 6 of 1536 bytes, at 6144 and 9216, lie on hT_all. Smaller hT_all leaves room: 14080 to 21760 touches neither lm_hT nor lm_xres (12288 to 13824), and ends where q2 begins.

~~~diff
--- a/src/common/arena.py
+++ b/src/common/arena.py
@@ -49,7 +49,7 @@
     q2=(21760, 3840),
     PTc=(39680, 3840),
     mix_tok=(27904, 2560),
-    hT_all=(6400, 7680),
+    hT_all=(14080, 7680),
     sdxl_part=(21760, 7680),
     ast_hT=(39680, 2304),
     ast_hid=(41984, 4608),
~~~

The race between lm_hT and hT_all will be gone, because the two no longer share bytes. The kernel will likely pass; the risk that remains is another write across the dies, such as lm_mix_all over hT_all, that only the former sums from all cores had ordered.

~~~text
tile_stack_ast_sdxl_stablelm.py: 37 modules, 2105 lines
Relative error of output 0 in the simulator: 3.789e-03
Relative error of output 1 in the simulator: 4.636e-03
Relative error of output 2 in the simulator: 4.658e-03
1 passed
~~~

The fix was run again with one part left out at a time (lines of the changed kernel):
- src/common/arena.py:52: needed; without it: E   concourse.bass_interp.WorkerRaceCondition: Worker process crashed during simulation: 1 (exit code 1), 2 (exit code 1), 3 (exit code 1), 4 (exit code 1)
- src/stablelm/plan.py:52: needed; without it: E   concourse.bass_interp.WorkerFailure: Worker process crashed during simulation: 1 (exit code 1), 2 (exit code 1), 3 (exit code 1), 4 (exit code 1), 5 (exit code 1), 6 (exit code 1), 7 (exit code 1)

## Why

Two faults lay on shared arena bytes. With b_gate and b_up at ten columns each, sdxl_cols took 320 bytes but lm_cols began 288 bytes after its start; the first run stopped in hidden on a read of sdxl_cols that met lm_cols. With lm_cols at 800, core 4's write of lm_hT raced with core 0's die send from hT_all. Moving hT_all passed; leaving out either edit failed. That the former sums had ordered this write is likely; no run isolates it.

The first try named memory.send, ast.gather and rotate as later risks, not the sums, which no longer cross from core 0 to core 4.

In these runs, two tile pairs on shared bytes failed, and the kernel passed once both pairs lay apart.

Read before the verdict: src/common/arena.py:1-80, src/common/arena.py:80-159, src/common/mlp.py:1-80, src/common/consts.py:1-60, src/sdxl/plan.py:1-75, lib/concourse/bass_interp_rust.pyi:440-500, src/common/exchange.py:1-75.
